# Will this change to a Trainium2 kernel pass its check?

The kernel runs 3 model parts in a row (gemma1b, dsv2, olmo1) on the 8 cores of one Trainium2 chip. It is written with Tile and Bass and kept as a source tree under src/, which a build step joins into one file. The check builds it, runs it in the instruction-level simulator with the race detector on, and compares the outputs with a reference. The source before the change passes.

## The change

~~~diff
--- a/src/common/exchange.py
+++ b/src/common/exchange.py
@@ -2,7 +2,7 @@
 from concourse.libnrt import get_dma_mask_from_physical, logical_to_physical_core_id, PhysicalAddress
 CHIP = [list(range(8))]
 class Round:
-    OPEN = 5
+    OPEN = 3
     def __init__(self, tc, into):
         self.tc, self.into, self.open = tc, into, []
     def __enter__(self):
--- a/src/common/ffn.py
+++ b/src/common/ffn.py
@@ -1,5 +1,5 @@
 from src.common.consts import ALU
-def lift(nc, s, banks, tiles, depth, gate, up, moving, act_fn, act, hidden, columns, split=0, root=None, twice=False):
+def lift(nc, s, banks, tiles, depth, gate, up, moving, act_fn, act, hidden, columns, split=0, root=None):
     pe, sc, dve = s.pe, s.act, s.dve
     ring, counts, fulls = 3 if split else len(banks), [], {}
     def products(bank, at, w, m, ks):
@@ -34,9 +34,7 @@
                 nc.scalar.wait_ge(dve.sem, counts[i - ring])
         lit = sc.up(nc.scalar.activation(into, got if root is None else into, act_fn))
         nc.vector.wait_ge(sc.sem, lit)
-        if twice:
-            nc.vector.wait_ge(dve.sem, dve.up(times_root(nc, into, into, root)))
-        counts.append(dve.up(nc.vector.tensor_tensor(hidden(m), into, second[:rows, at : at + columns], ALU.mult)))
+        counts.append(dve.up(nc.vector.tensor_tensor(hidden(m), act(i % ring)[:rows, :columns], second[:rows, at : at + columns], ALU.mult)))
         if i + ring >= len(tiles) and (not split or len(tiles) <= ring):
             s.free(dve, counts[-1], bank, *[second] * bool(wide))
     return counts
@@ -120,6 +118,11 @@
     if halves or sent:
         for line in last_of:
             s.tick(line)
+def warm(env, bank, weights, count):
+    with env.lanes.section("warm", [env.c.ident, weights, bank]) as s:
+        for _ in range(count):
+            last = env.nc.tensor.matmul(bank[:, :512], env.c.ident[:, :], weights[:, 0, :512], start=True, stop=True)
+        s.pe.up(last)
 def lower_waiting(nc, s, outs, depth, down, hidden, place, columns):
     for n in outs:
         bank, at = place(n)
--- a/src/common/stream.py
+++ b/src/common/stream.py
@@ -1,6 +1,5 @@
 class Stream:
     DEPTH = 8
-    TURN = 24000
     def __init__(self, tc):
         self.tc, self.turn = tc, 0
         self.sems = [tc.alloc_semaphore(f"stream{i}") for i in range(self.DEPTH)]
@@ -21,7 +20,7 @@
     def batch(self, *loads, queue=None):
         queue = queue or self.tc.nc.sync
         sem = self.sems[self.turn % self.DEPTH]
-        loads = [piece for load in loads for piece in self._cut(*load)]
+        loads = list(loads)
         tensors = list({id(load[0]): load[0] for load in loads}.values())
         with self.tc.tile_critical(name=f"load{self.turn}", done={(sem, 16 * len(loads)): [t[:] for t in tensors]}):
             if self.need:
@@ -30,15 +29,6 @@
             for tensor, source, *dst in loads:
                 queue.dma_start(dst[0] if dst else tensor[:], source).then_inc(sem, 16)
         self.turn += 1
-    def _cut(self, tensor, source, *dst):
-        into = dst[0] if dst else tensor[:]
-        if len(into.shape) < 3:
-            return [(tensor, source, into)]
-        rows, row = into.shape[1], 2 * into.shape[0] // 16
-        for n in into.shape[2:]:
-            row *= n
-        step = max(1, self.TURN // row)
-        return [(tensor, source[:, at : min(at + step, rows)], into[:, at : min(at + step, rows)]) for at in range(0, rows, step)]
     def run(self, batches):
         for loads in batches:
             self.batch(*loads)
--- a/src/common/warm.py
+++ /dev/null
@@ -1,10 +0,0 @@
-COLUMNS = 512
-def spin(nc, c, bank, count):
-    wide = c.ident[:, :].unsqueeze(1).to_broadcast([128, COLUMNS // 128, 128])
-    for _ in range(count):
-        last = nc.tensor.matmul(bank[:, :COLUMNS], c.ident[:, :], wide, start=True, stop=True)
-    return last
-def section(env, bank, count):
-    with env.lanes.section("warm", [env.c.ident, bank]) as s:
-        s.pe.up(spin(env.nc, env.c, bank, count))
-
--- a/src/dsv2/attn_out.py
+++ b/src/dsv2/attn_out.py
@@ -7,9 +7,9 @@
     a, z = (FIRST, OWN) if second else (0, FIRST)
     t = z - a
     parts, n = ((m.sums0, m.sums1), SPLIT) if second else ((m.sumsx,), TILES)
-    sq, outs, root = (m.sqb, (m.h2b0, m.h2b1), m.rsb) if second else (m.sqa, (m.h2a,), m.rsa)
-    banks, total = ((b[2], b[4]), b[5]) if second else ((b[0],), b[1])
-    uses = [*parts, m.x1, sq, root, *outs, m.y0a, c.ident, c.ones, c.gain, c.eps, total, *banks] + [m.hall2a, m.ha] * second
+    xg, sq, out = (m.xgb, m.sqb, m.h2b) if second else (m.xga, m.sqa, m.h2a)
+    banks, total = ((b[7], b[5]), b[6]) if second else ((b[0],), b[1])
+    uses = [*parts, m.x1, sq, xg, m.rs, out, m.y0a, c.ident, c.ones, c.gain, c.eps, total, *banks] + [m.hall2a, m.ha] * second
     with lanes.section("dsv2.attn_out", uses) as s:
         pe, act, dve = s.pe, s.act, s.dve
         s.warm()
@@ -28,14 +28,16 @@
             squared.append(act.up(norms.squares(nc, sq[:, tiles, :], m.x1[:, tiles, a:z])))
             nc.vector.wait_ge(dve.sem, x1)
             gains = norms.over_tokens(gain(c, "dsv2_g_m")[:, tiles], t)
-            s.free(dve, dve.up(nc.vector.tensor_tensor(outs[i][:], m.x1[:, tiles, a:z], gains, ALU.mult)), outs[i])
-        if second:
-            s.free(dve, ffn_pack(nc, s, m), m.ha)
+            scaled = dve.up(nc.vector.tensor_tensor(xg[:, tiles, :], m.x1[:, tiles, a:z], gains, ALU.mult))
         for k in range(TILES):
             if k % n == 0:
                 nc.tensor.wait_ge(act.sem, squared[k // n])
             last = nc.tensor.matmul(total[:, :t], c.ones[:, :], sq[:, k, :], start=k == 0, stop=k == TILES - 1)
-        s.free(act, norms.root(nc, s, root[:], total[:, :t], c.eps[:, 2:3], (pe, pe.up(last))), root)
-        s.tick(act)
+        root = norms.root(nc, s, m.rs[:, a:z], total[:, :t], c.eps[:, 2:3], (pe, pe.up(last)))
+        if second:
+            s.free(dve, ffn_pack(nc, s, m), m.ha)
+        nc.vector.wait_ge(act.sem, root)
+        nc.vector.wait_ge(dve.sem, scaled)
+        s.free(dve, dve.up(nc.vector.tensor_tensor(out[:], xg[:], norms.over_tiles(m.rs[:, a:z], TILES), ALU.mult)), out)
         s.tick(dve)
 
--- a/src/dsv2/ffn.py
+++ b/src/dsv2/ffn.py
@@ -6,25 +6,26 @@
     for t in tensors:
         env.nc.gpsimd.memset(t[:, 8 * 684 :], 0.0)
 def prepare_lower(env, m):
-    env.nc.gpsimd.memset(m.down[:, 5, :], 0.0)
+    for t in (m.down0, m.down1):
+        env.nc.gpsimd.memset(t[:, 5, :], 0.0)
 def _lift(nc, s, m, banks, tiles, hid, moving, columns, split):
     return ffn.lift(
         nc, s, banks, tiles, TILES,
         *(lambda i, k, w=w: w[k // 8][:, 684 * (k % 8) + 128 * i : 684 * (k % 8) + 128 * i + 128] for w in ((m.gate0, m.gate1), (m.up0, m.up1))),
         moving,
-        ACT.Silu, lambda i: m.act[:, i, :], lambda i: hid[: HIDDEN_ROWS[i], i, :], columns, split, m.rootsb[:], twice=True,
+        ACT.Silu, lambda i: m.act[:, i, :], lambda i: hid[: HIDDEN_ROWS[i], i, :], columns, split,
     )
 def _lower(nc, s, m, banks, outs, hid, out, ready, columns, beside=None, halves=None, sent=()):
     ffn.lower(
         nc, s, banks, outs, 6,
-        lambda n, k: m.down[:, k, 128 * n : 128 * n + 128],
+        lambda n, k: (m.down0, m.down1)[n // SPLIT][:, k, 128 * (n % SPLIT) : 128 * (n % SPLIT) + 128],
         lambda k: hid[:, k, :], ready,
         out, columns, lambda bank: bank.rearrange("p (c t) -> p c t", c=8), halves, beside=beside, sent=sent,
     )
 def lift(env, m):
     nc, b = env.nc, env.banks
     n, last_rows = 8 * FIRST, HIDDEN_ROWS[-1]
-    with env.lanes.section("dsv2.lift", [m.ha, m.gate0, m.gate1, m.up0, m.up1, m.rootsa, m.act, m.hida, *b[:7]]) as s:
+    with env.lanes.section("dsv2.lift", [m.ha, m.gate0, m.gate1, m.up0, m.up1, m.act, m.hida, *b[:7]]) as s:
         pe, act, dve = s.pe, s.act, s.dve
         clear = dve.up(nc.vector.memset(m.hida[:, 5, :], 0.0))
         tiles = range(len(HIDDEN_ROWS))
@@ -39,14 +40,11 @@
         for i in tiles:
             products(b[1 + i][:, :n], i, slice(0, 1), (m.up0, m.up1))
         ups = [pe.up(products(b[1 + i][:, :n], i, slice(1, 2), (m.up0, m.up1))) for i in tiles]
+        nc.scalar.wait_ge(pe.sem, gates)
         lit = m.act[:].rearrange("p a b -> p (a b)")
-        for rows, first, last in ((128, 0, 5), (last_rows, 5, 6)):
-            some = lambda ap: ap[:rows, n * first : n * last].rearrange("p (i c) -> p i c", c=n)
-            nc.vector.wait_ge(pe.sem, gates)
-            nc.scalar.wait_ge(dve.sem, dve.up(ffn.times_root(nc, some(lit), some(b[0]), m.rootsa[:])))
-            nc.vector.wait_ge(act.sem, act.up(nc.scalar.activation(some(lit), some(lit), ACT.Silu)))
-            done = dve.up(ffn.times_root(nc, some(lit), some(lit), m.rootsa[:]))
-        nc.vector.wait_ge(dve.sem, done)
+        nc.scalar.activation(lit[:, : 5 * n], b[0][:, : 5 * n], ACT.Silu)
+        done = act.up(nc.scalar.activation(lit[:last_rows, 5 * n : 6 * n], b[0][:last_rows, 5 * n : 6 * n], ACT.Silu))
+        nc.vector.wait_ge(act.sem, done)
         nc.vector.wait_ge(dve.sem, clear)
         for i in tiles:
             rows = HIDDEN_ROWS[i]
@@ -54,24 +52,25 @@
             dve.up(nc.vector.tensor_tensor(m.hida[:rows, i, :], lit[:rows, n * i : n * i + n], b[1 + i][:rows, :n], ALU.mult))
 def lower(env, m):
     nc, b = env.nc, env.banks
-    with env.lanes.section("dsv2.lower", [m.hida, m.down, m.parta, *b[:4]]) as s:
+    with env.lanes.section("dsv2.lower", [m.hida, m.down0, m.down1, m.parta, *b[:4]]) as s:
         _lower(nc, s, m, b[:4], range(TILES), m.hida, lambda n: m.parta[:, :, n, :], (), 8 * FIRST, sent=m.parta)
 def pack(nc, s, m):
     return s.dve.up(nc.vector.tensor_copy(m.ha[:].rearrange("p n (c t) -> p c n t", c=8), m.hall2a[:]))
 def pack_more(env, m):
-    for arrived, out in ((m.hall2b0, m.hb0), (m.hall2b1, m.hb1)):
-        with env.lanes.section("dsv2.pack_more", [arrived, out]) as s:
-            s.dve.up(env.nc.vector.tensor_copy(out[:].rearrange("p n (c t) -> p c n t", c=8), arrived[:]))
+    for half, out in enumerate((m.hb0, m.hb1)):
+        with env.lanes.section("dsv2.pack_more", [m.hall2b, out]) as s:
+            tiles = slice(SPLIT * half, SPLIT * half + SPLIT)
+            s.dve.up(env.nc.vector.tensor_copy(out[:].rearrange("p n (c t) -> p c n t", c=8), m.hall2b[:, :, tiles, :]))
 def lift_piece(env, m, first, last, split=0):
     nc, banks = env.nc, env.banks[:6] if split else env.banks[5 : 5 + min(3, last - first)]
-    with env.lanes.section("dsv2.lift", [m.hb0, m.hb1, m.gate0, m.gate1, m.up0, m.up1, m.rootsb, m.act, m.hidb, *banks]) as s:
+    with env.lanes.section("dsv2.lift", [m.hb0, m.hb1, m.gate0, m.gate1, m.up0, m.up1, m.act, m.hidb, *banks]) as s:
         if last == len(HIDDEN_ROWS):
             nc.vector.wait_ge(s.dve.sem, s.dve.up(nc.vector.memset(m.hidb[:, 5, :], 0.0)))
         _lift(nc, s, m, banks, TILES_ROWS[first:last], m.hidb, lambda k: (m.hb0, m.hb1)[k // SPLIT][:, k % SPLIT, :], 8 * (OWN - FIRST), split)
 def lower_piece(env, m, first, last, beside=((), lambda s: None)):
     nc, b = env.nc, env.banks
-    parts = m.partb0, m.partb1
+    parts, downs = (m.partb0, m.partb1), (m.down0, m.down1)
     halves = range(first // SPLIT, (last - 1) // SPLIT + 1)
-    with env.lanes.section("dsv2.lower", [m.hidb, m.down, *(parts[h] for h in halves), *b[5 : 5 + min(3, last - first)], *beside[0]]) as s:
-        _lower(nc, s, m, b[5:8], range(first, last), m.hidb, lambda n: parts[n // SPLIT][:, :, n % SPLIT, :], (), 8 * (OWN - FIRST), beside[1](s), (SPLIT, *parts) if len(halves) > 1 else None, parts[halves[-1]] if last in (SPLIT, TILES) else ())
+    with env.lanes.section("dsv2.lower", [m.hidb, *(t[h] for t in (downs, parts) for h in halves), *b[5 : 5 + min(3, last - first)], *beside[0]]) as s:
+        _lower(nc, s, m, b[5:8], range(first, last), m.hidb, lambda n: parts[n // SPLIT][:, :, n % SPLIT, :], (), 8 * (OWN - FIRST), beside[1](s), (SPLIT, *parts) if len(halves) > 1 else None, parts[1] if last == TILES else ())
 
--- a/src/dsv2/layer.py
+++ b/src/dsv2/layer.py
@@ -35,6 +35,9 @@
             out.append((t, rows(env, name)[:, 8 * i : 8 * i + 8, :], t[:, : 8 * 684].rearrange("p (k n) -> p k n", k=8)))
     return out
 def lower_loads(env, m):
-    down = env.ins["dsv2_w_down"]
-    return [(m.down, down[:640, :].rearrange("(k p) n -> p k n", p=128), m.down[:, :5, :]), (m.down, down[640:, :], m.down[:44, 5, :])]
+    out = []
+    for i, t in enumerate((m.down0, m.down1)):
+        down = env.ins["dsv2_w_down"][:, 1024 * i : 1024 * i + 1024]
+        out.append([(t, down[:640, :].rearrange("(k p) n -> p k n", p=128), t[:, :5, :]), (t, down[640:, :], t[:44, 5, :])])
+    return out
 
--- a/src/dsv2/plan.py
+++ b/src/dsv2/plan.py
@@ -9,13 +9,16 @@
     "gate1": (W + 127616, [128, 5568], BF16),
     "up0": (W, [128, 5568], BF16),
     "up1": (W + 11136, [128, 5568], BF16),
-    "down": (W + 22272, [128, 6, 2048], BF16),
+    "down0": (W + 22272, [128, 6, 1024], BF16),
+    "down1": (W + 34560, [128, 6, 1024], BF16),
     "wtmp": (A + 39712, [128, 2, 384], F32),
     "y0a": (CONST + 5536, [128, 9, 32], BF16),
     "yall": (W + 138752, [128, 8, 9, 32], BF16),
     "sqall": (W + 143360, [128, 9, 256], BF16),
     "rsq": (A + 53952, [128, 2], F32),
     "yg": (A + 25152, [128, 16, 32], BF16),
+    "xga": (A + 13280, [128, 16, 6], F32),
+    "xgb": (A + 13664, [128, 16, 26], F32),
     "sq": (A + 15328, [128, 9, 32], BF16),
     "sqa": (A + 15328, [128, 16, 6], BF16),
     "sqb": (A + 15520, [128, 16, 26], BF16),
@@ -46,15 +49,9 @@
     "sums1": (A + 27712, [128, 8, 8, 26], BF16),
     "x1": (A + 32480, [128, 16, 32], F32),
     "h2a": (A + 16352, [128, 16, 6], BF16),
-    "h2b0": (A + 16544, [128, 8, 26], BF16),
-    "h2b1": (A + 16960, [128, 8, 26], BF16),
-    "rsa": (A + 13280, [128, 6], F32),
-    "rsb": (A + 13312, [128, 26], F32),
-    "rootsa": (CONST + 6112, [128, 8, 6], F32),
-    "rootsb": (CONST + 2592, [128, 8, 26], F32),
+    "h2b": (A + 16544, [128, 16, 26], BF16),
     "hall2a": (A + 3328, [128, 8, 16, 6], BF16),
-    "hall2b0": (A + 4864, [128, 8, 8, 26], BF16),
-    "hall2b1": (A + 8192, [128, 8, 8, 26], BF16),
+    "hall2b": (A + 4864, [128, 8, 16, 26], BF16),
     "ha": (A + 17504, [128, 16, 48], BF16),
     "hb0": (A + 37088, [128, 8, 208], BF16),
     "hb1": (A + 40416, [128, 8, 208], BF16),
--- a/src/gemma1b/attn_out.py
+++ b/src/gemma1b/attn_out.py
@@ -1,5 +1,5 @@
 from src.common.consts import ALU, EPS, GELU, gain
-from src.common import norms, warm
+from src.common import norms
 from src.gemma1b.config import FIRST, HEADS, OWN, SPLIT, TILES, TURN
 def run(env, m):
     nc, lanes, c, b = env.nc, env.lanes, env.c, env.banks
@@ -21,7 +21,6 @@
         sq = act.up(norms.squares(nc, halves(m.sq[:]), y))
         nc.tensor.wait_ge(act.sem, sq)
         total = pe.up(norms.total(nc, c.ones, b[7][:, :OWN], lambda k: m.sq[:, k, :], TILES))
-        warm.spin(nc, c, b[5], 6)
         nc.vector.wait_ge(act.sem, sq)
         nc.vector.wait_ge(dve.sem, xtg)
         for out, gains in ((m.ygg, m.gg[:]), (m.xg, gain(c, "gemma1b_g_a2"))):
--- a/src/gemma1b/ffn.py
+++ b/src/gemma1b/ffn.py
@@ -16,8 +16,7 @@
         ACT.Gelu_apprx_tanh, lambda i: m.act[:, i, :], lambda i: hid[: ROWS[i], i, :], columns, root=root,
     )
 def _down(m):
-    first = m.down0.shape[1]
-    return lambda n, k: (m.down0[:, k, :] if k < first else m.down1[: ROWS[k], k - first, :])[:, 128 * n : 128 * n + 128]
+    return lambda n, k: m.down0[: ROWS[k], k, 128 * n : 128 * n + 128] if n < SPLIT else m.down1[: ROWS[k], k, 128 * (n - SPLIT) : 128 * (n - SPLIT) + 128]
 def _lower(nc, s, m, banks, outs, hid, out, ready, columns, halves=None, between=None):
     ffn.lower(
         nc, s, banks, outs, len(ROWS), _down(m),
@@ -49,7 +48,7 @@
 def leave_lower(env, m):
     nc, banks = env.nc, [env.banks[i] for i in LOWER_WAIT]
     first = 4 * len(banks)
-    with env.lanes.section("gemma.leave", [m.hidb, m.down0, m.down1, m.partb, *banks, env.banks[3]]) as s:
+    with env.lanes.section("gemma.leave", [m.hidb, m.down1, m.partb, *banks, env.banks[3]]) as s:
         wide = lambda bank, n: bank[:, : MORE * n].rearrange("p (n c t) -> p c n t", n=n, c=8)
         s.act.up(nc.scalar.copy(m.partb[:, :, 0:4, :], wide(banks[0], 4)))
         s.dve.up(nc.vector.tensor_copy(m.partb[:, :, 4:8, :], wide(banks[1], 4)))
--- a/src/gemma1b/layer.py
+++ b/src/gemma1b/layer.py
@@ -1,4 +1,4 @@
-from src.gemma1b.config import EARLY, HIDDEN_TILES, LATE
+from src.gemma1b.config import EARLY, HIDDEN_TILES, LATE, SPLIT, WIDTH
 def rows(env, name):
     return env.ins["gemma1b_" + name].rearrange("(k p) n -> p k n", p=128)
 def attention_loads(env, m):
@@ -9,8 +9,12 @@
     up = rows(env, "w_up")
     return (m.gate, rows(env, "w_gate")), (m.up0, up[:, :LATE, :]), (m.up1, up[:, LATE:, :])
 def lower_loads(env, m):
-    full, tail, first = len(HIDDEN_TILES) - 1, HIDDEN_TILES[-1][1], m.down0.shape[1]
-    down = env.ins["gemma1b_w_down"]
-    body = down[: 128 * full, :].rearrange("(k p) n -> p k n", p=128)
-    return [(m.down0, body[:, :first, :])], [(m.down1, body[:, first:, :], m.down1[:, : full - first, :]), (m.down1, down[128 * full :, :], m.down1[:tail, full - first, :])]
+    full = len(HIDDEN_TILES) - 1
+    tail = HIDDEN_TILES[-1][1]
+    out = []
+    for t, columns in ((m.down0, slice(0, 128 * SPLIT)), (m.down1, slice(128 * SPLIT, WIDTH))):
+        down = env.ins["gemma1b_w_down"][:, columns]
+        body = down[: 128 * full, :].rearrange("(k p) n -> p k n", p=128)
+        out.append([(t, body, t[:, :full, :]), (t, down[128 * full :, :], t[:tail, full, :])])
+    return out
 
--- a/src/gemma1b/plan.py
+++ b/src/gemma1b/plan.py
@@ -8,8 +8,8 @@
     "gate": (W + 22080, [128, 9, 864], BF16),
     "up0": (W + 37632, [128, 4, 864], BF16),
     "up1": (W + 44544, [128, 5, 864], BF16),
-    "down0": (W + 53184, [128, 2, 1152], BF16),
-    "down1": (W + 57792, [128, 5, 1152], BF16),
+    "down0": (W + 53184, [128, 7, 640], BF16),
+    "down1": (W + 62144, [128, 7, 512], BF16),
     "xo": (A, [128, 1152], BF16),
     "xt": (A + 2304, [128, 9, 48], F32),
     "sq": (A + 4032, [128, 9, 48], BF16),
--- a/src/olmo1/entry.py
+++ b/src/olmo1/entry.py
@@ -2,8 +2,8 @@
 from src.common.consts import ALU, gain
 from src.olmo1.config import OWN, TILES, WIDTH
 def start(env, m, x):
-    nc, c, bank = env.nc, env.c, env.banks[7]
-    with env.lanes.section("olmo.centre", [x, m.mean, m.cen, m.h, m.sq, c.ones, c.gain, bank]) as s:
+    nc, c, bank = env.nc, env.c, env.banks[6]
+    with env.lanes.section("olmo.centre", [x, m.mean, m.cen, m.cg, m.sq, c.ones, c.gain, bank]) as s:
         pe, act, dve = s.pe, s.act, s.dve
         s.warm()
         mine = x[:, :, :OWN]
@@ -15,12 +15,14 @@
         nc.scalar.wait_ge(dve.sem, cen)
         s.free(act, act.up(norms.squares(nc, m.sq[:], m.cen[:])), m.sq)
         nc.vector.wait_ge(dve.sem, cen)
-        s.free(dve, dve.up(nc.vector.tensor_tensor(m.h[:], m.cen[:], norms.over_tokens(gain(c, "olmo1_g_a"), OWN), ALU.mult)), m.h)
-        s.tick(dve)
+        s.free(dve, dve.up(nc.vector.tensor_tensor(m.cg[:], m.cen[:], norms.over_tokens(gain(c, "olmo1_g_a"), OWN), ALU.mult)), m.cg)
 def finish(env, m):
-    nc, c, bank = env.nc, env.c, env.banks[6]
-    with env.lanes.section("olmo.entry", [m.sq, m.rs, c.ones, c.eps, bank]) as s:
+    nc, c, bank = env.nc, env.c, env.banks[7]
+    with env.lanes.section("olmo.entry", [m.cg, m.sq, m.rs, m.h, c.ones, c.eps, bank]) as s:
+        s.warm()
         total = s.pe.up(norms.total(nc, c.ones, bank[:, :OWN], lambda k: m.sq[:, k, :], TILES))
-        s.free(s.act, norms.root(nc, s, m.rs[:], bank[:, :OWN], c.eps[:, 2:3], (s.pe, total)), m.rs)
-        s.tick(s.act)
+        root = norms.root(nc, s, m.rs[:, :OWN], bank[:, :OWN], c.eps[:, 2:3], (s.pe, total))
+        nc.vector.wait_ge(s.act.sem, root)
+        s.free(s.dve, s.dve.up(nc.vector.tensor_tensor(m.h[:], m.cg[:], norms.over_tiles(m.rs[:, :OWN], TILES), ALU.mult)), m.h)
+        s.tick(s.dve)
 
--- a/src/olmo1/plan.py
+++ b/src/olmo1/plan.py
@@ -1,4 +1,4 @@
-from src.common.arena import BF16, CONST, F32, WEIGHT as W, WORK as A
+from src.common.arena import BF16, F32, WEIGHT as W, WORK as A
 TABLE = {
     **{f"k{i}": (W + 71424 + 6144 * i, [128, 24, 128], BF16) for i in range(4)},
     **{f"v{i}": (W + 46848 + 6144 * i, [128, 24, 128], BF16) for i in range(4)},
@@ -9,9 +9,9 @@
     "wo1": (W + 146944, [128, 8, 256], BF16),
     "mean": (A + 3264, [128, 6], F32),
     "cen": (A + 2496, [128, 16, 6], F32),
+    "cg": (A + 2880, [128, 16, 6], F32),
     "sq": (A + 20320, [128, 16, 6], BF16),
-    "rs": (A + 20704, [128, 6], F32),
-    "roots": (CONST + 6304, [128, 8, 6], F32),
+    "rs": (A + 20704, [128, 8], F32),
     "h": (A + 20512, [128, 16, 6], BF16),
     "hall": (A + 13280, [128, 8, 16, 6], BF16),
     "hp": (A + 17504, [128, 16, 48], BF16),
--- a/src/olmo1/scores.py
+++ b/src/olmo1/scores.py
@@ -6,7 +6,8 @@
     nc, c, b = env.nc, env.c, env.banks
     keys = (m.k0, m.k1, m.k2, m.k3)
     def steps(s):
-        yield
+        for _ in range(12):
+            yield
         nc.tensor.matmul(b[3][:PAIRS, 0:1], m.prod[:, :], c.ones32[:, :], start=True, stop=True)
         for pair in range(PAIRS):
             chunk, at = divmod(cached(pair), CHUNK)
--- a/src/olmo1/token.py
+++ b/src/olmo1/token.py
@@ -1,9 +1,8 @@
-from src.common.ffn import times_root
 from src.common.consts import ALU
 from src.olmo1.config import HEADS, PAIRS, SEQS, TILES
 def run(env, m):
     nc, lanes, c, b = env.nc, env.lanes, env.c, env.banks
-    uses = [m.hall, m.hp, m.wq, m.wk, m.wv, m.qk, m.turned, m.qr, m.vt, m.prod, m.roots, c.turn64, c.gain, *b[:3]]
+    uses = [m.hall, m.hp, m.wq, m.wk, m.wv, m.qk, m.turned, m.qr, m.vt, m.prod, c.turn64, c.gain, *b[:3]]
     with lanes.section("olmo.token", uses) as s:
         pe, act, dve = s.pe, s.act, s.dve
         nc.tensor.wait_ge(dve.sem, dve.up(nc.vector.tensor_copy(m.hp[:].rearrange("p n (c t) -> p c n t", c=8), m.hall[:])))
@@ -20,16 +19,13 @@
                 qk = act.up(nc.scalar.copy(m.qk[:], b[0][:, : 2 * PAIRS]))
         nc.tensor.wait_ge(act.sem, qk)
         swapped = pe.up(nc.tensor.matmul(b[2][:, : 2 * PAIRS], c.turn64[:, :], m.qk[:, :], start=True, stop=True))
-        groups = lambda ap: ap.rearrange("p (i c) -> p i c", c=SEQS)
+        nc.scalar.wait_ge(pe.sem, full)
+        act.up(nc.scalar.copy(m.vt[:], b[1][:, :PAIRS]))
         nc.vector.wait_ge(pe.sem, swapped)
         t = dve.up(nc.vector.tensor_scalar(m.turned[:], b[2][:, : 2 * PAIRS], c.gain[:, 93:94], None, ALU.mult))
         nc.vector.wait_ge(act.sem, qk)
         nc.vector.wait_ge(dve.sem, t)
-        t = dve.up(nc.vector.scalar_tensor_tensor(m.turned[:], b[0][:, : 2 * PAIRS], c.gain[:, 92:93], m.turned[:], ALU.mult, ALU.add))
-        nc.vector.wait_ge(dve.sem, t)
-        t = dve.up(times_root(nc, groups(m.qr[:]), groups(m.turned[:]), m.roots[:]))
+        t = dve.up(nc.vector.scalar_tensor_tensor(m.qr[:], b[0][:, : 2 * PAIRS], c.gain[:, 92:93], m.turned[:], ALU.mult, ALU.add))
         nc.vector.wait_ge(dve.sem, t)
         dve.up(nc.vector.tensor_tensor(m.prod[:], m.qr[:, :PAIRS], m.qr[:, PAIRS:], ALU.mult))
-        nc.vector.wait_ge(pe.sem, full)
-        dve.up(times_root(nc, groups(m.vt[:]), groups(b[1][:, :PAIRS]), m.roots[:]))
 
--- a/src/schedule.py
+++ b/src/schedule.py
@@ -28,7 +28,7 @@
 import src.olmo1.plan as o_plan
 import src.olmo1.scores as o_scores
 import src.olmo1.token as o_token
-from src.common import setup, warm
+from src.common import ffn, setup
 from src.common.consts import GELU, LOG_EXP, SILU
 from src.common.env import Env
 from src.common.exchange import Round, on_rank0
@@ -79,20 +79,21 @@
         r.scatter(2, g.yhead1[:])
         stream.sent(env.lanes)
         stream.gate()
-        stream.run(([lifts[2]], g_layer.lower_loads(env, g)[0]))
+        stream.batch(lifts[2])
         g_attn_out.run(env, g)
         r.gather(3, g.h2[:])
         r.gather(5, g.root[:], "R p t -> S p R t")
         stream.sent(env.lanes, [g.pause])
         r.gather(4, g.h2c[:])
         r.gather(6, g.rootc[:], "R p t -> S p R t")
-        warm.section(env, env.banks[7], 3)
+        ffn.warm(env, env.banks[7], g.gate, 5)
         setup.fill_rest(nc, env.lanes, env.arena, env.c, t)
 def gemma_ffn(env, g, d):
     stream = env.stream
     stream.gate()
+    down0, down1 = g_layer.lower_loads(env, g)
     more = d_layer.attention_loads(env, d)
-    stream.run((g_layer.lower_loads(env, g)[1], [more["w_q"]], [more["w_kv"]], [more["w_lift"]], more["w_o"]))
+    stream.run((down0, down1, [more["w_q"]], [more["w_kv"]], [more["w_lift"]], more["w_o"]))
     d_ffn.prepare(env, d.gate0, d.gate1, d.up0)
     d_keys.prepare(env, d)
     tensors, queries = d_layer.fold(env, d)
@@ -120,7 +121,7 @@
         tensors, queries = d_layer.fold(env, d)
         d_latent.run(env, d, (tensors, lambda s: queries(s, range(FOLDED, GEMMA_TILES))))
         r.gather(3, d.lat[:])
-        stream.sent(env.lanes, arrived=[d.yall])
+        stream.sent(env.lanes)
         stream.gate()
         stream.run([load] for load in lifts[1:3])
         g_ffn.lift_waiting(env, g, 4, 5, 6)
@@ -139,8 +140,7 @@
     d_scores.run(env, d, g_ffn.lower_waiting(env, g))
 def dsv2_out(env, d, g, o):
     stream = env.stream
-    into = [d.sumsx[:], d.sums0[:], d.sums1[:], d.hall2a[:], d.hall2b0[:], d.hall2b1[:], d.rootsa[:], d.rootsb[:], g.sumsb[:]]
-    with Round(env.tc, into) as r:
+    with Round(env.tc, [d.sumsx[:], d.sums0[:], d.sums1[:], d.hall2a[:], d.hall2b[:], g.sumsb[:]]) as r:
         d_mix.start(env, d)
         r.scatter(0, d.partx[:])
         d_mix.products(env, d, 0)
@@ -149,22 +149,19 @@
         r.scatter(2, d.part1[:])
         d_attn_out.run(env, d, False)
         r.gather(3, d.h2a[:])
-        r.gather(6, d.rsa[:], "R p t -> S p R t")
         g_ffn.leave_lower(env, g)
-        r.scatter(8, g.partb[:])
+        r.scatter(5, g.partb[:])
         d_attn_out.run(env, d, True)
-        r.gather(4, d.h2b0[:])
-        r.gather(5, d.h2b1[:])
-        r.gather(7, d.rsb[:], "R p t -> S p R t")
+        r.gather(4, d.h2b[:])
         stream.sent(env.lanes, [g.pause])
         env.nc.scalar.preload_act_table_set(SILU)
         d_ffn.lift(env, d)
 def dsv2_ffn(env, d, g, o):
     stream = env.stream
     stream.gate()
-    stream.batch(*d_layer.lower_loads(env, d))
+    stream.run(d_layer.lower_loads(env, d))
     more = o_layer.loads(env, o)
-    stream.run((more["k"][:2], more["k"][2:], more["qkv"][:1], more["qkv"][1:]))
+    stream.run((more["k"][:2], more["k"][2:]))
     env.nc.scalar.preload_act_table_set(LOG_EXP)
     g_fold.start(env, g)
     d_ffn.pack_more(env, d)
@@ -178,21 +175,22 @@
 def tail(env, g, d, o, outs):
     nc, tc = env.nc, env.tc
     y0, y1 = g_output.buffer(env), d_output.buffers(env)
-    into = [d.sumsa[:], o.hall[:], o.mixall[:], d.sumsb0[:], d.sumsb1[:], o.res[:], y0[:], y1[0][:], y1[1][:], o.rows[:], o.roots[:]]
+    into = [d.sumsa[:], o.hall[:], o.mixall[:], d.sumsb0[:], d.sumsb1[:], o.res[:], y0[:], y1[0][:], y1[1][:], o.rows[:]]
     with Round(tc, into) as r:
         r.scatter(0, d.parta[:])
+        env.stream.sent(env.lanes)
+        env.stream.gate()
         more = o_layer.loads(env, o)
+        env.stream.run((more["qkv"][:1], more["qkv"][1:]))
         g_output.own(env, g, y0)
         r.to_rank0(6, g.nat[:48, :], g_output.place(y0))
-        d_ffn.lift_piece(env, d, 3, 5)
+        d_ffn.lift_piece(env, d, 3, 6)
+        nc.scalar.preload_act_table_set(LOG_EXP)
         d_fold.first(env, d)
         o_entry.start(env, o, d.y1t)
+        o_entry.finish(env, o)
         r.gather(1, o.h[:])
-        d_ffn.lift_piece(env, d, 5, 6)
-        nc.scalar.preload_act_table_set(LOG_EXP)
-        o_entry.finish(env, o)
-        r.gather(10, o.rs[:], "R p t -> S p R t")
-        env.stream.sent(env.lanes, arrived=[o.hall])
+        env.stream.sent(env.lanes)
         env.stream.gate()
         env.stream.run((more["v"][:2], more["v"][2:], more["wo"]))
         r.scatter(5, d.y1t[:, :, 0:6].rearrange("p (s n) t -> p s n t", s=8))
@@ -200,11 +198,11 @@
             o_cache.run(env, o, chunk)
         d_ffn.lower_piece(env, d, 0, 4)
         o_token.run(env, o)
-        d_ffn.lower_piece(env, d, 4, 8)
+        d_ffn.lower_piece(env, d, 4, 9)
         r.scatter(3, d.partb0[:])
-        d_ffn.lower_piece(env, d, 8, 13, o_scores.products(env, o))
+        d_ffn.lower_piece(env, d, 9, 14, o_scores.products(env, o, each=4))
         o_scores.weights(env, o)
-        d_ffn.lower_piece(env, d, 13, 16)
+        d_ffn.lower_piece(env, d, 14, 16)
         r.scatter(4, d.partb1[:])
         o_scores.flip(env, o)
         o_mix.run(env, o)
@@ -220,7 +218,7 @@
         o_output.project(env, o)
         r.to_rank0(9, o.y[:48, :], o_output.place(o.rows))
         o_output.store_own(env, o, outs[2])
-        settle(env, d.sumsa, d.down, o.hall, o.mix, d.nat0, d.sumsb0, d.sumsb1, o.pt, o.pm, o.p, o.new, o.st, o.s, o.hp, o.t, o.inv, o.vt, o.qr, o.prod,
+        settle(env, d.sumsa, d.down0, d.down1, o.hall, o.mix, d.nat0, d.sumsb0, d.sumsb1, o.pt, o.pm, o.p, o.new, o.st, o.s, o.hp, o.t, o.inv, o.vt, o.qr, o.prod,
                d.hidb, d.partb0, d.partb1, o.k0, o.k1, o.k2, o.k3, o.v0, o.v1, o.v2, o.v3, o.wq, o.wk, o.wv, *env.banks[:6])
         on_rank0(tc, lambda: (d_output.store(env, y1, 1, outs[1]), o_output.store(env, o, outs[2])))
         settle(env, d.nat1, d.y1t, o.y, o.yt, o.mixall, o.res, o.wo0, o.wo1, *env.banks[6:])
~~~

## Review

The diff rewrites Stream.batch, which drops _cut, and lowers Round.OPEN from 5 to 3 in exchange.py. This look starts from the hunk of src/common/stream.py. How do sent, gate and batch order loads against tiles, and which semaphore counts do they await?

~~~text
$ cat -n src/common/stream.py | sed -n '1,60p'
1	class Stream:
2	    DEPTH = 8
3	    TURN = 24000
4	    def __init__(self, tc):
5	        self.tc, self.turn = tc, 0
6	        self.sems = [tc.alloc_semaphore(f"stream{i}") for i in range(self.DEPTH)]
7	        self.left, self.ticks, self.need = tc.alloc_semaphore("left"), 0, 0
8	    def sent(self, lanes, pause=(), arrived=()):
9	        pool = self.tc.nc.gpsimd
10	        if arrived:
11	            pool.keepalive_nop([pool.lower_ap(t[:]) for t in arrived])
12	        with lanes.section("sent", list(pause[:1])) as s:
13	            s.pool.up(self.tc.nc.gpsimd.nop())
14	            for t in pause:
15	                self.tc.nc.gpsimd.wait_ge(s.pool.sem, s.pool.n)
16	                s.pool.up(self.tc.nc.gpsimd.memset(t[:], 0.0))
17	            self.tc.nc.gpsimd.nop().then_inc(self.left, 1)
18	        self.ticks += 1
19	    def gate(self):
20	        self.need = self.ticks
21	    def batch(self, *loads, queue=None):
22	        queue = queue or self.tc.nc.sync
23	        sem = self.sems[self.turn % self.DEPTH]
24	        loads = [piece for load in loads for piece in self._cut(*load)]
25	        tensors = list({id(load[0]): load[0] for load in loads}.values())
26	        with self.tc.tile_critical(name=f"load{self.turn}", done={(sem, 16 * len(loads)): [t[:] for t in tensors]}):
27	            if self.need:
28	                queue.wait_ge(self.left, self.need)
29	                self.need = 0
30	            for tensor, source, *dst in loads:
31	                queue.dma_start(dst[0] if dst else tensor[:], source).then_inc(sem, 16)
32	        self.turn += 1
33	    def _cut(self, tensor, source, *dst):
34	        into = dst[0] if dst else tensor[:]
35	        if len(into.shape) < 3:
36	            return [(tensor, source, into)]
37	        rows, row = into.shape[1], 2 * into.shape[0] // 16
38	        for n in into.shape[2:]:
39	            row *= n
40	        step = max(1, self.TURN // row)
41	        return [(tensor, source[:, at : min(at + step, rows)], into[:, at : min(at + step, rows)]) for at in range(0, rows, step)]
42	    def run(self, batches):
43	        for loads in batches:
44	            self.batch(*loads)
45	def pieces(tensor, source, cuts, dst=None):
46	    dst = tensor[:] if dst is None else dst
47	    edges = [0, *cuts, source.shape[1]]
48	    return [(tensor, source[:, a:z, :], dst[:, a:z, :]) for a, z in zip(edges, edges[1:])]
~~~

Lines 21 to 32 show that a batch waits on the semaphore left only if gate set need, that each dma_start adds 16 to one of 8 semaphores, and that done names 16 times the number of loads. The other hunk at the start of the diff sets Round.OPEN to 3. What does OPEN bound in exchange.py, and which waits and memory does a Round depend on?

~~~text
$ cat -n src/common/exchange.py | sed -n '1,75p'
1	from concourse import mybir
2	from concourse.libnrt import get_dma_mask_from_physical, logical_to_physical_core_id, PhysicalAddress
3	CHIP = [list(range(8))]
4	class Round:
5	    OPEN = 5
6	    def __init__(self, tc, into):
7	        self.tc, self.into, self.open = tc, into, []
8	    def __enter__(self):
9	        self.ctx = self.tc.collective(replica_groups=CHIP, shared_outs=self.into, sems=2 * len(self.into))
10	        self.cc = self.ctx.__enter__()
11	        return self
12	    def __exit__(self, *exc):
13	        if exc[0] is None:
14	            self._end(0)
15	        return self.ctx.__exit__(*exc)
16	    def _end(self, but):
17	        while len(self.open) > but:
18	            sem, mine = self.open.pop(0)
19	            self.cc.wait_inc(sem, self.tc.nc.gpsimd.remote_dma_broadcast_local_sem_inc, acquire_for_writing=[mine], block_collective=True)
20	    def _send(self, i, mine, **how):
21	        self._end(self.OPEN)
22	        ended = self.cc.sems[len(self.into) + i]
23	        count = self.cc.remote_dma_broadcast_einops(self.into[i], mine, remote_sem=self.cc.sems[i], local_sem=ended, **how)
24	        self.open.append((ended, mine))
25	        self.cc.wait_inc(self.cc.sems[i], count, acquire=[self.into[i]])
26	    def gather(self, i, mine, pattern="R p n t -> S p R n t"):
27	        self._send(i, mine, repeat=pattern)
28	    def scatter(self, i, mine, pattern="R p S n t -> S p R n t"):
29	        self._send(i, mine, rearrange=pattern)
30	    def last_send(self):
31	        return self.cc.last_trigger
32	    def to_rank0(self, i, mine, place):
33	        tc, cc, every = self.tc, self.cc, self.into[i]
34	        for arm in tc.SwitchCoreId(engines=[mybir.EngineType.Pool], n=128):
35	            rank = arm.logical % 8
36	            if rank:
37	                pid, rid, mask = _route(arm, 0)
38	                cc.remote_dma(place(rank), mine, remote_sem=cc.sems[i], pid=pid, routing_id=rid, dma_engine_mask=mask)
39	            else:
40	                phys = [logical_to_physical_core_id(arm.logical + r, arm.node_id_4) for r in range(8)]
41	                total = sum(get_dma_mask_from_physical(p, phys[0]).bit_count() for p in phys[1:])
42	                cc.wait_inc(cc.sems[i], total, acquire=[every])
43	def _route(arm, rank):
44	    phys = logical_to_physical_core_id(arm.logical - arm.logical % 8 + rank, arm.node_id_4)
45	    to = PhysicalAddress.from_phys(phys, node_id=arm.node_id_4)
46	    return to.pnc, to.rid, get_dma_mask_from_physical(int(arm) % 128, phys)
47	def on_rank0(tc, body):
48	    for arm in tc.SwitchCoreId(engines=[mybir.EngineType.SP], n=128):
49	        if arm.logical % 8 == 0:
50	            body()
~~~

Lines 16 to 25 show that OPEN bounds the unacknowledged sends and that a lower OPEN brings forward the waits on local send completion; arrivals are waited for separately with acquire on into[i]. The diff moves tiles in src/dsv2/plan.py. Which tiles lie at the bytes of down0, down1, xga and xgb?

~~~text
$ cat -n src/dsv2/plan.py | sed -n '1,75p'
1	from src.common.arena import BF16, CONST, F32, WEIGHT as W, WORK as A
2	TABLE = {
3	    "wkv": (W + 69312, [128, 16, 576], BF16),
4	    "wq": (W + 87744, [128, 16, 384], BF16),
5	    "wqr": (W + 100032, [128, 9, 128], BF16),
6	    "lift": (W + 104128, [128, 4, 512], BF16),
7	    "wo": (W + 108224, [128, 2, 2048], BF16),
8	    "gate0": (W + 116480, [128, 5568], BF16),
9	    "gate1": (W + 127616, [128, 5568], BF16),
10	    "up0": (W, [128, 5568], BF16),
11	    "up1": (W + 11136, [128, 5568], BF16),
12	    "down": (W + 22272, [128, 6, 2048], BF16),
13	    "wtmp": (A + 39712, [128, 2, 384], F32),
14	    "y0a": (CONST + 5536, [128, 9, 32], BF16),
15	    "yall": (W + 138752, [128, 8, 9, 32], BF16),
16	    "sqall": (W + 143360, [128, 9, 256], BF16),
17	    "rsq": (A + 53952, [128, 2], F32),
18	    "yg": (A + 25152, [128, 16, 32], BF16),
19	    "sq": (A + 15328, [128, 9, 32], BF16),
20	    "sqa": (A + 15328, [128, 16, 6], BF16),
21	    "sqb": (A + 15520, [128, 16, 26], BF16),
22	    "lv": (A + 13280, [128, 4, 256], BF16),
23	    "rs": (A + 17376, [128, 32], F32),
24	    "lat": (A + 17504, [128, 5, 32], BF16),
25	    "latg": (A + 17824, [128, 4, 32], F32),
26	    "lsq": (A + 18336, [128, 4, 32], BF16),
27	    "lrs": (A + 18592, [128, 32], F32),
28	    "mixa": (A + 18720, [128, 2, 48], BF16),
29	    "mixb": (A + 18912, [128, 2, 208], BF16),
30	    "latall": (A + 29920, [128, 8, 5, 32], BF16),
31	    "q": (A + 32480, [128, 3, 256], BF16),
32	    "kn": (A + 34016, [128, 2, 256], BF16),
33	    "kr": (A + 16352, [128, 2, 256], BF16),
34	    "v": (A + 36064, [128, 2, 256], BF16),
35	    "t": (A + 47008, [128, 2, 256], F32),
36	    "kt": (A + 20736, [128, 2, 256], F32),
37	    "sm": (W + 146944, [128, 4, 256], F32),
38	    "st": (A + 53888, [128, 16], F32),
39	    "p": (W + 138752, [128, 4, 256], BF16),
40	    "pt": (W + 144896, [128, 2, 2, 256], BF16),
41	    "partx": (A + 37088, [128, 8, 16, 6], BF16),
42	    "part0": (A + 38624, [128, 8, 8, 26], BF16),
43	    "part1": (A + 41952, [128, 8, 8, 26], BF16),
44	    "sumsx": (A + 22848, [128, 8, 16, 6], BF16),
45	    "sums0": (A + 24384, [128, 8, 8, 26], BF16),
46	    "sums1": (A + 27712, [128, 8, 8, 26], BF16),
47	    "x1": (A + 32480, [128, 16, 32], F32),
48	    "h2a": (A + 16352, [128, 16, 6], BF16),
49	    "h2b0": (A + 16544, [128, 8, 26], BF16),
50	    "h2b1": (A + 16960, [128, 8, 26], BF16),
51	    "rsa": (A + 13280, [128, 6], F32),
52	    "rsb": (A + 13312, [128, 26], F32),
53	    "rootsa": (CONST + 6112, [128, 8, 6], F32),
54	    "rootsb": (CONST + 2592, [128, 8, 26], F32),
55	    "hall2a": (A + 3328, [128, 8, 16, 6], BF16),
56	    "hall2b0": (A + 4864, [128, 8, 8, 26], BF16),
57	    "hall2b1": (A + 8192, [128, 8, 8, 26], BF16),
58	    "ha": (A + 17504, [128, 16, 48], BF16),
59	    "hb0": (A + 37088, [128, 8, 208], BF16),
60	    "hb1": (A + 40416, [128, 8, 208], BF16),
61	    "act": (A + 34560, [128, 3, 208], F32),
62	    "hida": (A + 19744, [128, 6, 48], BF16),
63	    "hidb": (A, [128, 6, 208], BF16),
64	    "parta": (A + 23232, [128, 8, 16, 6], BF16),
65	    "sumsa": (A + 24768, [128, 8, 16, 6], BF16),
66	    "partb0": (A + 37920, [128, 8, 8, 26], BF16),
67	    "partb1": (A + 41248, [128, 8, 8, 26], BF16),
68	    "sumsb0": (A + 44576, [128, 8, 8, 26], BF16),
69	    "sumsb1": (A + 47904, [128, 8, 8, 26], BF16),
70	    "y1t": (A + 51232, [128, 16, 32], BF16),
71	    "nat0": (A + 23232, [128, 1024], BF16),
72	    "nat1": (A + 20736, [128, 1024], BF16),
73	}
~~~

This look follows from the hunks of src/schedule.py, where sends, gates and loads are moved. In which order do stream.sent, stream.gate and the loads stand around the hunks, and which sections stand between them?

~~~text
$ cat -n src/schedule.py | sed -n '50,129p'
50	def gemma_attention(env, g, d, t):
51	    nc, tc, stream = env.nc, env.tc, env.stream
52	    wk0, wk1, wq, wv, wo = g_layer.attention_loads(env, g)
53	    nc.scalar.preload_act_table_set(LOG_EXP)
54	    pid = nc.sync.partition_id()
55	    norm, *gains = setup.first_gains(env.ins, t)
56	    for loads in ([norm], [wk0], [wk1], gains):
57	        stream.batch(*loads, queue=nc.scalar)
58	    rows = g_entry.own_rows(env.ins, g, pid), g_entry.query_rows(env.ins, g, pid)
59	    stream.run(([rows[0]], setup.own_angles(env.ins, t, pid), [wv], [rows[1]], [wq], setup.query_angles(env.ins, env.c, t, pid)))
60	    setup.identity(nc, env.lanes, env.c, t)
61	    with Round(tc, [g.kvall[:], g.ysums0[:], g.ysums1[:], g.hall[:], g.hallc[:], g.roots[:], g.rootsc[:]]) as r:
62	        g_entry.own(env, g, t)
63	        setup.fill_gains(nc, env.lanes, env.arena, env.c, t)
64	        setup.fill_own(nc, env.lanes, env.arena, env.c, t)
65	        g_keys.run(env, g, t)
66	        r.gather(0, g.kvo[:])
67	        stream.sent(env.lanes)
68	        stream.gate()
69	        lifts = g_layer.lift_loads(env, g)
70	        stream.run(([wo], [lifts[0]], [lifts[1]]))
71	        setup.fill_queries(nc, env.lanes, env.arena, env.c, t)
72	        setup.mask(nc, env.lanes, env.c, t)
73	        g_queries.run(env, g)
74	        g_entry.residual(env, g)
75	        g_scores.run(env, g)
76	        setup.load_rest(nc, env.ins, env.c, t)
77	        g_mix.run(env, g)
78	        r.scatter(1, g.yhead0[:])
79	        r.scatter(2, g.yhead1[:])
80	        stream.sent(env.lanes)
81	        stream.gate()
82	        stream.run(([lifts[2]], g_layer.lower_loads(env, g)[0]))
83	        g_attn_out.run(env, g)
84	        r.gather(3, g.h2[:])
85	        r.gather(5, g.root[:], "R p t -> S p R t")
86	        stream.sent(env.lanes, [g.pause])
87	        r.gather(4, g.h2c[:])
88	        r.gather(6, g.rootc[:], "R p t -> S p R t")
89	        warm.section(env, env.banks[7], 3)
90	        setup.fill_rest(nc, env.lanes, env.arena, env.c, t)
91	def gemma_ffn(env, g, d):
92	    stream = env.stream
93	    stream.gate()
94	    more = d_layer.attention_loads(env, d)
95	    stream.run((g_layer.lower_loads(env, g)[1], [more["w_q"]], [more["w_kv"]], [more["w_lift"]], more["w_o"]))
96	    d_ffn.prepare(env, d.gate0, d.gate1, d.up0)
97	    d_keys.prepare(env, d)
98	    tensors, queries = d_layer.fold(env, d)
99	    def late(s, i):
100	        if i == 3:
101	            env.nc.scalar.preload_act_table_set(LOG_EXP)
102	        elif i > 4:
103	            queries(s, [i - 5])
104	    g_ffn.first(env, g, tensors, late)
105	def dsv2_attention(env, d, g, o):
106	    nc, tc, stream = env.nc, env.tc, env.stream
107	    lifts = d_layer.lift_loads(env, d)
108	    with Round(tc, [g.sumsa0[:], g.sumsa1[:], d.yall[:], d.latall[:]]) as r:
109	        r.scatter(0, g.parta0[:])
110	        r.scatter(1, g.parta1[:])
111	        stream.sent(env.lanes)
112	        stream.gate()
113	        stream.batch(lifts[0])
114	        g_ffn.lift_waiting(env, g, 0, 1, 2)
115	        g_fold.start(env, g, 0)
116	        g_fold.start(env, g, 1)
117	        g_fold.finish(env, g, False, d.y0a)
118	        g_ffn.lift_waiting(env, g, 3)
119	        r.gather(2, d.y0a[:])
120	        tensors, queries = d_layer.fold(env, d)
121	        d_latent.run(env, d, (tensors, lambda s: queries(s, range(FOLDED, GEMMA_TILES))))
122	        r.gather(3, d.lat[:])
123	        stream.sent(env.lanes, arrived=[d.yall])
124	        stream.gate()
125	        stream.run([load] for load in lifts[1:3])
126	        g_ffn.lift_waiting(env, g, 4, 5, 6)
127	        nc.scalar.preload_act_table_set(GELU)
128	        g_ffn.leave_waiting(env, g)
129	        d_ffn.prepare(env, d.up1)
~~~

This look also follows from the hunks of src/schedule.py, from the dsv2 part to the tail. Which sections stand before and after the loads of wq, wk, wv and v?

~~~text
$ cat -n src/schedule.py | sed -n '130,209p'
130	        d_ffn.prepare_lower(env, d)
131	        stream.batch(lifts[3])
132	        nc.scalar.preload_act_table_set(LOG_EXP)
133	        d_queries.squares(env, d)
134	        d_queries.products(env, d)
135	        d_queries.turn(env, d)
136	        d_keys.rotary(env, d)
137	        d_keys.run(env, d)
138	    env.nc.gpsimd.tensor_copy(env.c.y0t[:, :, :OWN], d.y0a[:])
139	    d_scores.run(env, d, g_ffn.lower_waiting(env, g))
140	def dsv2_out(env, d, g, o):
141	    stream = env.stream
142	    into = [d.sumsx[:], d.sums0[:], d.sums1[:], d.hall2a[:], d.hall2b0[:], d.hall2b1[:], d.rootsa[:], d.rootsb[:], g.sumsb[:]]
143	    with Round(env.tc, into) as r:
144	        d_mix.start(env, d)
145	        r.scatter(0, d.partx[:])
146	        d_mix.products(env, d, 0)
147	        r.scatter(1, d.part0[:])
148	        d_mix.products(env, d, 1)
149	        r.scatter(2, d.part1[:])
150	        d_attn_out.run(env, d, False)
151	        r.gather(3, d.h2a[:])
152	        r.gather(6, d.rsa[:], "R p t -> S p R t")
153	        g_ffn.leave_lower(env, g)
154	        r.scatter(8, g.partb[:])
155	        d_attn_out.run(env, d, True)
156	        r.gather(4, d.h2b0[:])
157	        r.gather(5, d.h2b1[:])
158	        r.gather(7, d.rsb[:], "R p t -> S p R t")
159	        stream.sent(env.lanes, [g.pause])
160	        env.nc.scalar.preload_act_table_set(SILU)
161	        d_ffn.lift(env, d)
162	def dsv2_ffn(env, d, g, o):
163	    stream = env.stream
164	    stream.gate()
165	    stream.batch(*d_layer.lower_loads(env, d))
166	    more = o_layer.loads(env, o)
167	    stream.run((more["k"][:2], more["k"][2:], more["qkv"][:1], more["qkv"][1:]))
168	    env.nc.scalar.preload_act_table_set(LOG_EXP)
169	    g_fold.start(env, g)
170	    d_ffn.pack_more(env, d)
171	    g_fold.finish(env, g, True, env.c.y0t)
172	    env.nc.scalar.preload_act_table_set(SILU)
173	    d_ffn.lift_piece(env, d, 0, 3, split=SPLIT)
174	    d_ffn.lower(env, d)
175	    g_output.rows(env, g)
176	def settle(env, *last):
177	    env.nc.sync.clobber_nop([env.nc.sync.lower_ap(t[:]) for t in last])
178	def tail(env, g, d, o, outs):
179	    nc, tc = env.nc, env.tc
180	    y0, y1 = g_output.buffer(env), d_output.buffers(env)
181	    into = [d.sumsa[:], o.hall[:], o.mixall[:], d.sumsb0[:], d.sumsb1[:], o.res[:], y0[:], y1[0][:], y1[1][:], o.rows[:], o.roots[:]]
182	    with Round(tc, into) as r:
183	        r.scatter(0, d.parta[:])
184	        more = o_layer.loads(env, o)
185	        g_output.own(env, g, y0)
186	        r.to_rank0(6, g.nat[:48, :], g_output.place(y0))
187	        d_ffn.lift_piece(env, d, 3, 5)
188	        d_fold.first(env, d)
189	        o_entry.start(env, o, d.y1t)
190	        r.gather(1, o.h[:])
191	        d_ffn.lift_piece(env, d, 5, 6)
192	        nc.scalar.preload_act_table_set(LOG_EXP)
193	        o_entry.finish(env, o)
194	        r.gather(10, o.rs[:], "R p t -> S p R t")
195	        env.stream.sent(env.lanes, arrived=[o.hall])
196	        env.stream.gate()
197	        env.stream.run((more["v"][:2], more["v"][2:], more["wo"]))
198	        r.scatter(5, d.y1t[:, :, 0:6].rearrange("p (s n) t -> p s n t", s=8))
199	        for chunk in range(4):
200	            o_cache.run(env, o, chunk)
201	        d_ffn.lower_piece(env, d, 0, 4)
202	        o_token.run(env, o)
203	        d_ffn.lower_piece(env, d, 4, 8)
204	        r.scatter(3, d.partb0[:])
205	        d_ffn.lower_piece(env, d, 8, 13, o_scores.products(env, o))
206	        o_scores.weights(env, o)
207	        d_ffn.lower_piece(env, d, 13, 16)
208	        r.scatter(4, d.partb1[:])
209	        o_scores.flip(env, o)
~~~

The diff of the schedule shows lower_piece(9, 14) beside products with each=4, a piece (4, 9) crossing the halves, and a tick of left after the scatter of parta. By the diff of the plan, xga spans A+13280 to 13664, xgb to 15328, where sqa begins; down0 ends at W+34560, where down1 begins. Where does ffn.lower take beside, its banks and halves?

~~~text
$ cat -n src/common/ffn.py | sed -n '1,80p'
1	from src.common.consts import ALU
2	def lift(nc, s, banks, tiles, depth, gate, up, moving, act_fn, act, hidden, columns, split=0, root=None, twice=False):
3	    pe, sc, dve = s.pe, s.act, s.dve
4	    ring, counts, fulls = 3 if split else len(banks), [], {}
5	    def products(bank, at, w, m, ks):
6	        for k in ks:
7	            last = nc.tensor.matmul(bank[: w(m, k).shape[-1], at : at + columns], w(m, k), moving(k), start=k == 0, stop=k == depth - 1)
8	        return last
9	    if split:
10	        for ks in (range(split), range(split, depth)):
11	            for i, (m, _) in enumerate(tiles[:ring]):
12	                products(banks[2 * i], 0, gate, m, ks)
13	                last = products(banks[2 * i + 1], 0, up, m, ks)
14	                if ks[-1] == depth - 1:
15	                    fulls[i] = pe.up(last)
16	    for i, (m, rows) in enumerate(tiles):
17	        wide = split and i < ring
18	        bank, second = (banks[2 * i], banks[2 * i + 1]) if wide else (banks[i % ring],) * 2
19	        at = 0 if wide else 256
20	        if not wide:
21	            if i >= ring:
22	                nc.tensor.wait_ge(dve.sem, counts[i - ring])
23	            products(bank, 0, gate, m, range(depth))
24	            fulls[i] = pe.up(products(bank, 256, up, m, range(depth)))
25	        into, got = act(i % ring)[:rows, :columns], bank[:rows, :columns]
26	        if root is not None:
27	            nc.vector.wait_ge(pe.sem, fulls[i])
28	            if i >= ring:
29	                nc.vector.wait_ge(dve.sem, counts[i - ring])
30	            nc.scalar.wait_ge(dve.sem, dve.up(times_root(nc, into, got, root)))
31	        else:
32	            nc.scalar.wait_ge(pe.sem, fulls[i])
33	            if i >= ring:
34	                nc.scalar.wait_ge(dve.sem, counts[i - ring])
35	        lit = sc.up(nc.scalar.activation(into, got if root is None else into, act_fn))
36	        nc.vector.wait_ge(sc.sem, lit)
37	        if twice:
38	            nc.vector.wait_ge(dve.sem, dve.up(times_root(nc, into, into, root)))
39	        counts.append(dve.up(nc.vector.tensor_tensor(hidden(m), into, second[:rows, at : at + columns], ALU.mult)))
40	        if i + ring >= len(tiles) and (not split or len(tiles) <= ring):
41	            s.free(dve, counts[-1], bank, *[second] * bool(wide))
42	    return counts
43	def times_root(nc, out, gates, root):
44	    rows, cores = out.shape[0], root.shape[1]
45	    root = root[:rows]
46	    if len(out.shape) == 2:
47	        split = lambda ap: ap.rearrange("p (c t) -> p c t", c=cores)
48	    else:
49	        split = lambda ap: ap.rearrange("p i (c t) -> p i c t", c=cores)
50	        root = root.unsqueeze(1).to_broadcast([rows, out.shape[1], *root.shape[1:]])
51	    return nc.vector.tensor_tensor(split(out), split(gates), root, ALU.mult)
52	def lift_waiting(nc, s, tiles, depth, gate, up, moving, place, columns):
53	    for i in tiles:
54	        bank, at = place(i)
55	        for w, first in ((gate, at), (up, at + columns)):
56	            for k in range(depth):
57	                last = nc.tensor.matmul(bank[: w(i, k).shape[-1], first : first + columns], w(i, k), moving(k), start=k == 0, stop=k == depth - 1)
58	    return s.pe.up(last)
59	def leave_waiting(nc, s, groups, columns, act_fn, act, hidden, root):
60	    ring, dve, lit, counts = act.shape[1], s.dve, [], []
61	    def views(j):
62	        bank, tiles, rows = groups[j]
63	        got = bank[:rows, : 2 * columns * len(tiles)].rearrange("p (i w c) -> p i w c", i=len(tiles), w=2)
64	        return act[:rows, j % ring, : columns * len(tiles)].rearrange("p (i c) -> p i c", i=len(tiles)), got
65	    def ready(j):
66	        into, got = views(j)
67	        if j >= ring:
68	            nc.vector.wait_ge(dve.sem, counts[j - ring])
69	        nc.scalar.wait_ge(dve.sem, dve.up(times_root(nc, into, got[:, :, 0, :], root)))
70	        lit.append(s.act.up(nc.scalar.activation(into, into, act_fn)))
71	    ready(0)
72	    for j, (bank, tiles, rows) in enumerate(groups):
73	        if j + 1 < len(groups):
74	            ready(j + 1)
75	        into, got = views(j)
76	        nc.vector.wait_ge(s.act.sem, lit[j])
77	        counts.append(dve.up(nc.vector.tensor_tensor(hidden(tiles)[:rows], into, got[:, :, 1, :], ALU.mult)))
78	        s.free(dve, counts[-1], bank)
79	def lower(nc, s, banks, outs, depth, down, hidden, ready, out, columns, view, halves=None, between=None, beside=None, sent=()):
80	    pe, sc, dve = s.pe, s.act, s.dve
~~~

This look follows from the hunk of src/olmo1/scores.py, where twelve empty steps are put before the first product. How do each and the steps divide?

~~~text
$ cat -n src/olmo1/scores.py | sed -n '1,60p'
1	from concourse import mybir
2	from src.common.arena import half
3	from src.common.consts import ACT, ALU
4	from src.olmo1.config import CHUNK, GROUPS, PAIRS, PARTS, RUN, SCALE, cached
5	def products(env, m, each=3):
6	    nc, c, b = env.nc, env.c, env.banks
7	    keys = (m.k0, m.k1, m.k2, m.k3)
8	    def steps(s):
9	        yield
10	        nc.tensor.matmul(b[3][:PAIRS, 0:1], m.prod[:, :], c.ones32[:, :], start=True, stop=True)
11	        for pair in range(PAIRS):
12	            chunk, at = divmod(cached(pair), CHUNK)
13	            last = nc.tensor.matmul(b[0][:, pair : pair + 1], keys[chunk][:, at, :], m.qr[:, pair : pair + 1], start=True, stop=True)
14	            if pair % each == each - 1 and pair < PAIRS - 1:
15	                yield
16	        nc.vector.wait_ge(s.pe.sem, s.pe.up(last))
17	        copied = s.dve.up(nc.vector.tensor_copy(m.s[:], b[0][:, :PAIRS]))
18	        for _ in range(5):
19	            yield
20	        nc.tensor.wait_ge(s.dve.sem, copied)
21	        done = s.pe.up(nc.tensor.transpose(b[1][:PAIRS, :128], m.s[:, :], c.ident32[:, :]))
22	        s.free(s.pe, done, b[1], b[3])
23	    return (*keys, m.qr, m.s, m.prod, c.ident32, c.ones32, b[0], b[1], b[3]), steps
24	def weights(env, m):
25	    nc, b = env.nc, env.banks
26	    with env.lanes.section("olmo.weights", [m.st, m.p, m.pm, m.new, env.c.pairs, b[1], b[3]]) as s:
27	        act, dve = s.act, s.dve
28	        st = lambda i: m.st[:PAIRS, i : i + 1]
29	        a = dve.up(nc.vector.reduce_max(st(0), b[1][:PAIRS, :128], axis=mybir.AxisListType.X))
30	        nc.vector.wait_ge(dve.sem, a)
31	        a = dve.up(nc.vector.tensor_tensor(st(1), st(0), b[3][:PAIRS, 0:1], ALU.max))
32	        nc.vector.wait_ge(dve.sem, a)
33	        a = dve.up(nc.vector.tensor_scalar(st(2), st(1), -SCALE, None, ALU.mult))
34	        nc.scalar.wait_ge(dve.sem, a)
35	        act.up(nc.scalar.activation(m.p[:PAIRS, :], b[1][:PAIRS, :128], ACT.Exp, bias=st(2), scale=SCALE))
36	        e = act.up(nc.scalar.activation(st(3), b[3][:PAIRS, 0:1], ACT.Exp, bias=st(2), scale=SCALE))
37	        nc.vector.wait_ge(act.sem, e)
38	        wide = lambda ap, at: ap.unsqueeze(at).to_broadcast([*ap.shape[:at], GROUPS if at == 2 else RUN, *ap.shape[at:]])
39	        weights = wide(m.p[:PAIRS, :].rearrange("p (j s) -> p j s", j=RUN), 2)
40	        mine = env.c.pairs[:PAIRS, :].unsqueeze(1).unsqueeze(3).to_broadcast([PAIRS, RUN, GROUPS, PARTS])
41	        dve.up(nc.vector.tensor_tensor(m.pm[:PAIRS], weights, mine, ALU.mult))
42	        dve.up(nc.vector.tensor_copy(m.new[:PAIRS, :], st(3).to_broadcast([PAIRS, 128])))
43	def flip(env, m):
44	    nc, c, b = env.nc, env.c, env.banks
45	    with env.lanes.section("olmo.flip", [m.pm, m.pt, m.new, c.ident, c.ident32, c.ones, b[2], b[4], b[6]]) as s:
46	        pe, act, dve = s.pe, s.act, s.dve
47	        flipped = []
48	        for j in range(RUN):
49	            bank = half((b[2], b[6])[j // 2])[:, PAIRS * (j % 2) : PAIRS * (j % 2) + PAIRS]
50	            last = nc.tensor.transpose(bank, m.pm[:PAIRS, j].rearrange("p g s -> p (g s)"), c.ident[:PAIRS, :PAIRS])
51	            if j % 2:
52	                flipped.append(pe.up(last))
53	        nc.tensor.matmul(b[4][:, :PAIRS], m.new[:PAIRS, :], c.ident32[:PAIRS, :PAIRS], start=True, stop=True)
54	        two = lambda i: m.pt[:, 2 * i : 2 * i + 2, :].rearrange("p j q -> p (j q)")
55	        nc.vector.wait_ge(pe.sem, flipped[0])
56	        plain = dve.up(nc.vector.tensor_copy(two(0), half(b[2])[:, : 2 * PAIRS]))
57	        nc.scalar.wait_ge(pe.sem, flipped[1])
58	        other = act.up(nc.scalar.copy(two(1), half(b[6])[:, : 2 * PAIRS]))
59	        nc.tensor.wait_ge(dve.sem, plain)
60	        nc.tensor.wait_ge(act.sem, other)
~~~

The lines of scores.py give one opening yield, a yield after each group of pairs but the last, and five after the copy; they do not show who drains steps. Lines 79 and 80 only open ffn.lower. In the rest, how often does lower advance beside, does it finish it, and how are banks, halves and sent freed?

~~~text
$ cat -n src/common/ffn.py | sed -n '79,140p'
79	def lower(nc, s, banks, outs, depth, down, hidden, ready, out, columns, view, halves=None, between=None, beside=None, sent=()):
80	    pe, sc, dve = s.pe, s.act, s.dve
81	    ring, freed, last_of = len(banks), [], {}
82	    def product(i, n, k):
83	        last = nc.tensor.matmul(banks[i % ring][:, :columns], down(n, k), hidden(k), start=k == 0, stop=k == depth - 1)
84	        full = pe.up(last) if k == depth - 1 else None
85	        if beside:
86	            next(beside, None)
87	        return full
88	    early = outs[: ring - 1] if ready else ()
89	    for i, n in enumerate(early):
90	        for k in range(depth - 1):
91	            if i == 0:
92	                nc.tensor.wait_ge(dve.sem, ready[min(max(k, 2), depth - 2)])
93	            product(i, n, k)
94	    for i, n in enumerate(outs):
95	        if i >= ring:
96	            line, count = freed[i - ring]
97	            nc.tensor.wait_ge(line.sem, count)
98	        if i == 0 and ready:
99	            nc.tensor.wait_ge(dve.sem, ready[depth - 1])
100	        for k in range(depth - 1 if i < len(early) else 0, depth):
101	            full = product(i, n, k)
102	        bank = banks[i % ring]
103	        if i % 2:
104	            nc.vector.wait_ge(pe.sem, full)
105	            freed.append((dve, dve.up(nc.vector.tensor_copy(out(n), view(bank[:, :columns])))))
106	        else:
107	            nc.scalar.wait_ge(pe.sem, full)
108	            freed.append((sc, sc.up(nc.scalar.copy(out(n), view(bank[:, :columns])))))
109	        last_of[freed[-1][0]] = freed[-1][1]
110	        if halves and n in (halves[0] - 1, outs[-1]):
111	            for line, count in last_of.items():
112	                s.free(line, count, halves[1] if n < halves[0] else halves[2])
113	        elif sent and n == outs[-1]:
114	            for line, count in last_of.items():
115	                s.free(line, count, sent)
116	        if between:
117	            between(i)
118	    for _ in beside or ():
119	        pass
120	    if halves or sent:
121	        for line in last_of:
122	            s.tick(line)
123	def lower_waiting(nc, s, outs, depth, down, hidden, place, columns):
124	    for n in outs:
125	        bank, at = place(n)
126	        for k in range(depth):
127	            last = nc.tensor.matmul(bank[:, at : at + columns], down(n, k), hidden(k), start=k == 0, stop=k == depth - 1)
128	    return s.pe.up(last)
129	def in_halves(split, first, second):
130	    return lambda n: first[:, :, n, :] if n < split else second[:, :, n - split, :]
131	def fold(nc, pe, ident, into, parts):
132	    for r in range(8):
133	        last = nc.tensor.matmul(into, ident[:, :], parts(r), start=r == 0, stop=r == 7)
134	    return pe.up(last)
~~~

This look follows from the hunks of src/olmo1/plan.py and src/gemma1b/plan.py, whose tiles share the W, A and CONST regions. Which offsets do the tiles of the olmo1 plan have, and which shapes, so that the moved and new tiles can be laid beside them?

~~~text
$ grep -rnE '^ +(\*\*\{f)?"[a-z0-9{}]+": \((W|A|CONST)|^(CONST|WEIGHT|WORK)|PAIRS =|^SPLIT =|LOWER_WAIT =|^FIRST|^OWN' src
src/olmo1/config.py:3:PAIRS = HEADS * SEQS
src/olmo1/plan.py:3:    **{f"k{i}": (W + 71424 + 6144 * i, [128, 24, 128], BF16) for i in range(4)},
src/olmo1/plan.py:4:    **{f"v{i}": (W + 46848 + 6144 * i, [128, 24, 128], BF16) for i in range(4)},
src/olmo1/plan.py:5:    "wq": (W + 96000, [128, 16, 256], BF16),
src/olmo1/plan.py:6:    "wk": (W + 104192, [128, 16, 256], BF16),
src/olmo1/plan.py:7:    "wv": (W + 138752, [128, 16, 256], BF16),
src/olmo1/plan.py:8:    "wo0": (W + 112384, [128, 8, 256], BF16),
src/olmo1/plan.py:9:    "wo1": (W + 146944, [128, 8, 256], BF16),
src/olmo1/plan.py:10:    "mean": (A + 3264, [128, 6], F32),
src/olmo1/plan.py:11:    "cen": (A + 2496, [128, 16, 6], F32),
src/olmo1/plan.py:12:    "sq": (A + 20320, [128, 16, 6], BF16),
src/olmo1/plan.py:13:    "rs": (A + 20704, [128, 6], F32),
src/olmo1/plan.py:14:    "roots": (CONST + 6304, [128, 8, 6], F32),
src/olmo1/plan.py:15:    "h": (A + 20512, [128, 16, 6], BF16),
src/olmo1/plan.py:16:    "hall": (A + 13280, [128, 8, 16, 6], BF16),
src/olmo1/plan.py:17:    "hp": (A + 17504, [128, 16, 48], BF16),
src/olmo1/plan.py:18:    "qk": (A + 14816, [128, 192], BF16),
src/olmo1/plan.py:19:    "turned": (A + 15200, [128, 192], F32),
src/olmo1/plan.py:20:    "qr": (A + 15968, [128, 192], BF16),
src/olmo1/plan.py:21:    "vt": (A + 16352, [128, 96], F32),
src/olmo1/plan.py:22:    "prod": (A + 16736, [128, 96], F32),
src/olmo1/plan.py:23:    "s": (A + 17120, [128, 96], F32),
src/olmo1/plan.py:24:    "st": (A + 17504, [128, 16], F32),
src/olmo1/plan.py:25:    "p": (A + 17568, [128, 128], BF16),
src/olmo1/plan.py:26:    "inv": (A + 17824, [128, 96], F32),
src/olmo1/plan.py:27:    "pm": (A + 11520, [128, 4, 4, 32], BF16),
src/olmo1/plan.py:28:    "pt": (A + 12544, [128, 4, 96], BF16),
src/olmo1/plan.py:29:    "new": (A + 18528, [128, 128], F32),
src/olmo1/plan.py:30:    "t": (A + 19040, [128, 96], F32),
src/olmo1/plan.py:31:    "mix": (A + 19424, [128, 2, 48], BF16),
src/olmo1/plan.py:32:    "mixall": (A + 52256, [128, 8, 2, 48], BF16),
src/olmo1/plan.py:33:    "res": (A + 30400, [128, 8, 2, 6], BF16),
src/olmo1/plan.py:34:    "yt": (A + 30592, [128, 96], BF16),
src/olmo1/plan.py:35:    "rows": (A + 7424, [128, 1792], BF16),
src/olmo1/plan.py:36:    "y": (A + 31296, [128, 256], BF16),
src/gemma1b/config.py:3:OWN = 48
src/gemma1b/config.py:4:SPLIT = 5
src/gemma1b/config.py:5:FIRST = 32
src/gemma1b/plan.py:3:    "wk0": (W, [128, 4, 256], BF16),
src/gemma1b/plan.py:4:    "wk1": (W + 2048, [128, 5, 256], BF16),
(213 lines in all)
~~~

Lines 118 and 119 drain beside, so the later steps still run; lines 110 to 112 free halves[1] at n=7 and halves[2] at n=8. The grep was cut at 40 lines and left out most of src/gemma1b/plan.py. Which gemma tiles lie at A+13280 to 15328 beside xga and xgb, and around down0 and down1?

~~~text
$ cat -n src/gemma1b/plan.py | sed -n '1,65p'
1	from src.common.arena import BF16, CONST, F32, WEIGHT as W, WORK as A
2	TABLE = {
3	    "wk0": (W, [128, 4, 256], BF16),
4	    "wk1": (W + 2048, [128, 5, 256], BF16),
5	    "wv": (W + 4608, [128, 9, 256], BF16),
6	    "wq": (W + 9216, [128, 9, 256], BF16),
7	    "wo": (W + 13824, [128, 2, 1152], BF16),
8	    "gate": (W + 22080, [128, 9, 864], BF16),
9	    "up0": (W + 37632, [128, 4, 864], BF16),
10	    "up1": (W + 44544, [128, 5, 864], BF16),
11	    "down0": (W + 53184, [128, 2, 1152], BF16),
12	    "down1": (W + 57792, [128, 5, 1152], BF16),
13	    "xo": (A, [128, 1152], BF16),
14	    "xt": (A + 2304, [128, 9, 48], F32),
15	    "sq": (A + 4032, [128, 9, 48], BF16),
16	    "xg": (A + 4896, [128, 9, 48], F32),
17	    "rs": (A + 49600, [128, 48], F32),
18	    "kprod": (A + 6624, [128, 4, 48], F32),
19	    "ksq": (A + 7392, [128, 2, 48], BF16),
20	    "krs": (A + 7584, [128, 48], F32),
21	    "kvo": (A + 7776, [128, 4, 48], BF16),
22	    "kvall": (A + 8160, [128, 8, 4, 48], BF16),
23	    "xgo": (A + 11232, [128, 9, 48], BF16),
24	    "xq": (W + 69312, [128, 2, 1152], BF16),
25	    "sqq": (W + 73920, [128, 9, 192], BF16),
26	    "xgq": (A + 20544, [128, 9, 192], BF16),
27	    "vt": (A + 47008, [128, 2, 384], BF16),
28	    "v": (A + 43168, [128, 3, 256], BF16),
29	    "qprod": (A + 15168, [128, 4, 192], F32),
30	    "qsq": (A + 18240, [128, 2, 192], BF16),
31	    "rq": (A + 19008, [128, 2], F32),
32	    "rs2": (A + 19072, [128, 48], F32),
33	    "pause": (W + 79744, [128, 1024], BF16),
34	    "qt": (A + 19776, [128, 2, 192], BF16),
35	    "sm": (A + 20544, [128, 2, 384], F32),
36	    "p": (A + 23616, [128, 2, 384], BF16),
37	    "qraw": (A + 25920, [128, 2, 192], F32),
38	    "kraw": (A + 27456, [128, 2, 48], F32),
39	    "pt": (A + 28224, [128, 3, 192], BF16),
40	    "st": (A + 29376, [128, 16], F32),
41	    "mix": (A + 29440, [128, 2, 192], BF16),
42	    "yhead0": (A + 15168, [128, 8, 5, 24], BF16),
43	    "yhead1": (A + 17088, [128, 8, 4, 24], BF16),
44	    "ysums0": (A + 49792, [128, 8, 5, 24], BF16),
45	    "ysums1": (A + 51712, [128, 8, 4, 24], BF16),
46	    "t": (A + 30208, [128, 9, 48], F32),
47	    "h2": (A + 31936, [128, 9, 32], BF16),
48	    "h2c": (A + 32512, [128, 9, 16], BF16),
49	    "x1": (A + 45280, [128, 9, 32], F32),
50	    "x1b": (CONST + 1920, [128, 9, 16], F32),
51	    "hall": (A + 32800, [128, 8, 9, 32], BF16),
52	    "hallc": (A + 37408, [128, 8, 9, 16], BF16),
53	    "roots": (A + 13280, [128, 8, 32], F32),
54	    "rootsc": (A + 14304, [128, 8, 16], F32),
55	    "eps2": (CONST + 2496, [128, 48], BF16),
56	    "root": (A + 14816, [128, 32], F32),
57	    "rootc": (A + 14944, [128, 16], F32),
58	    "xtg": (A + 20544, [128, 9, 48], F32),
59	    "ygg": (A + 22272, [128, 9, 48], F32),
60	    "gg": (A + 24000, [128, 9], F32),
61	    "act": (A, [128, 3, 256], F32),
62	    "hida": (A + 3072, [128, 7, 256], BF16),
63	    "hidb": (A + 52096, [128, 7, 128], BF16),
64	    "parta0": (A + 6912, [128, 8, 5, 32], BF16),
65	    "parta1": (A + 9472, [128, 8, 4, 32], BF16),
~~~

This look follows from the hunks of src/gemma1b/ffn.py, where leave_lower stops naming down0 and _down chooses by column. Which output tiles do the first, waiting and leaving lower parts take, which sections name down0, and which banks wait?

~~~text
$ cat -n src/gemma1b/ffn.py | sed -n '1,75p'
1	from src.common import ffn
2	from src.common.consts import ACT
3	from src.gemma1b.config import FIRST, HIDDEN_TILES, LATE, OWN, SPLIT, TILES
4	TILES_ROWS = [(i, rows) for i, (_, rows) in enumerate(HIDDEN_TILES)]
5	AT = [at for at, _ in HIDDEN_TILES]
6	ROWS = [rows for _, rows in HIDDEN_TILES]
7	MORE = 8 * (OWN - FIRST)
8	WAIT = {0: (0, 1), 1: (2, 3), 2: (4, 5), 4: (6,)}
9	LOWER_WAIT = (6, 7)
10	def _weights(m):
11	    gate = lambda i, k: m.gate[:, k, AT[i] : AT[i] + ROWS[i]]
12	    return gate, lambda i, k: m.up0[:, k, AT[i] : AT[i] + ROWS[i]] if k < LATE else m.up1[:, k - LATE, AT[i] : AT[i] + ROWS[i]]
13	def _lift(nc, s, m, banks, tiles, hid, moving, columns, root):
14	    return ffn.lift(
15	        nc, s, banks, tiles, TILES, *_weights(m), moving,
16	        ACT.Gelu_apprx_tanh, lambda i: m.act[:, i, :], lambda i: hid[: ROWS[i], i, :], columns, root=root,
17	    )
18	def _down(m):
19	    first = m.down0.shape[1]
20	    return lambda n, k: (m.down0[:, k, :] if k < first else m.down1[: ROWS[k], k - first, :])[:, 128 * n : 128 * n + 128]
21	def _lower(nc, s, m, banks, outs, hid, out, ready, columns, halves=None, between=None):
22	    ffn.lower(
23	        nc, s, banks, outs, len(ROWS), _down(m),
24	        lambda k: hid[: ROWS[k], k, :], ready,
25	        out, columns, lambda bank: bank.rearrange("p (c t) -> p c t", c=8), halves, between,
26	    )
27	def first(env, m, more, late):
28	    nc, b = env.nc, env.banks
29	    uses = [m.hall, m.roots, m.gate, m.up0, m.up1, m.down0, m.down1, m.act, m.hida, m.parta0, m.parta1, *b[:7]]
30	    uses += {id(t): t for t in more}.values()
31	    with env.lanes.section("gemma.ffn", uses) as s:
32	        s.warm()
33	        ready = _lift(nc, s, m, b[0:3], TILES_ROWS, m.hida, lambda k: m.hall[:, :, k, :], 8 * FIRST, m.roots[:])
34	        out = ffn.in_halves(SPLIT, m.parta0, m.parta1)
35	        _lower(nc, s, m, b[3:7], range(TILES), m.hida, out, ready, 8 * FIRST, (SPLIT, m.parta0, m.parta1), lambda i: late(s, i))
36	def lift_waiting(env, m, *tiles):
37	    place = {i: (env.banks[b], 2 * MORE * j) for b, group in WAIT.items() for j, i in enumerate(group)}
38	    banks = {id(place[i][0]): place[i][0] for i in tiles}.values()
39	    with env.lanes.section("gemma.lift", [m.hallc, m.gate, m.up0, m.up1, *banks]) as s:
40	        ffn.lift_waiting(env.nc, s, tiles, TILES, *_weights(m), lambda k: m.hallc[:, :, k, :], place.get, MORE)
41	def leave_waiting(env, m):
42	    groups = [(env.banks[b], tiles, ROWS[tiles[-1]]) for b, tiles in WAIT.items()]
43	    with env.lanes.section("gemma.leave", [m.act, m.hidb, m.rootsc, *(bank for bank, _, _ in groups)]) as s:
44	        ffn.leave_waiting(env.nc, s, groups, MORE, ACT.Gelu_apprx_tanh, m.act, lambda tiles: m.hidb[:, tiles[0] : tiles[-1] + 1, :], m.rootsc[:])
45	def lower_waiting(env, m):
46	    banks = [env.banks[i] for i in LOWER_WAIT]
47	    work = lambda s: ffn.lower_waiting(env.nc, s, range(len(banks) * 4), len(ROWS), _down(m), lambda k: m.hidb[: ROWS[k], k, :], lambda n: (banks[n // 4], MORE * (n % 4)), MORE)
48	    return (m.hidb, m.down0, m.down1, *banks), work
49	def leave_lower(env, m):
50	    nc, banks = env.nc, [env.banks[i] for i in LOWER_WAIT]
51	    first = 4 * len(banks)
52	    with env.lanes.section("gemma.leave", [m.hidb, m.down0, m.down1, m.partb, *banks, env.banks[3]]) as s:
53	        wide = lambda bank, n: bank[:, : MORE * n].rearrange("p (n c t) -> p c n t", n=n, c=8)
54	        s.act.up(nc.scalar.copy(m.partb[:, :, 0:4, :], wide(banks[0], 4)))
55	        s.dve.up(nc.vector.tensor_copy(m.partb[:, :, 4:8, :], wide(banks[1], 4)))
56	        last = ffn.lower_waiting(nc, s, range(first, TILES), len(ROWS), _down(m), lambda k: m.hidb[: ROWS[k], k, :], lambda n: (env.banks[3], MORE * (n - first)), MORE)
57	        nc.scalar.wait_ge(s.pe.sem, last)
58	        s.act.up(nc.scalar.copy(m.partb[:, :, first:, :], wide(env.banks[3], TILES - first)))
~~~

Line 56 reads from n=8 on, thus down1 alone, and g.down0 and g.down1 end at W+62144 and W+69312; the plan lines up to 65 show no late gemma tile over xga, though later lines stay unread. The diff deletes warm.py and several names. Does any line outside the hunks still use them, and do norms.over_tiles and the called helpers exist?

~~~text
$ grep -rnE 'over_tiles|import.*warm|warm\.|_cut|\bm\.down\b|\bd\.down\b|h2b|rs[ab]\b|rootsb|m\.rsa|\bcg\b|def (root|settle)|ffn_pack|"(sumsb|partb|sumsa0|sumsa1|nat|hn|yt)"|Stream\(|\.batch\(|gate_width' src
src/olmo1/plan.py:34:    "yt": (A + 30592, [128, 96], BF16),
src/olmo1/entry.py:14:        cen = dve.up(nc.vector.tensor_tensor(m.cen[:], mine, norms.over_tiles(m.mean[:], TILES), ALU.add))
src/gemma1b/plan.py:66:    "partb": (A, [128, 8, 9, 16], BF16),
src/gemma1b/plan.py:67:    "sumsa0": (A + 20544, [128, 8, 5, 32], BF16),
src/gemma1b/plan.py:68:    "sumsa1": (A + 23104, [128, 8, 4, 32], BF16),
src/gemma1b/plan.py:69:    "sumsb": (A + 49792, [128, 8, 9, 16], BF16),
src/gemma1b/plan.py:72:    "nat": (A + 20736, [128, 1152], BF16),
src/gemma1b/fold.py:33:        scaled = s.dve.up(nc.vector.tensor_tensor(yg, yg, norms.over_tiles(m.rs2[:, :t], TILES), ALU.mult))
src/gemma1b/attn_out.py:2:from src.common import norms, warm
src/gemma1b/attn_out.py:24:        warm.spin(nc, c, b[5], 6)
src/gemma1b/attn_out.py:33:        times = lambda ap, g: nc.vector.tensor_tensor(m.t[:, :, g], ap[:, :, g], norms.over_tiles(m.rs[:, g], TILES), ALU.mult)
src/gemma1b/keys.py:36:        dve.up(nc.vector.tensor_tensor(m.kvo[:, 0:2, :], m.kraw[:], norms.over_tiles(m.krs[:], 2), ALU.mult))
src/gemma1b/keys.py:40:        s.free(dve, dve.up(nc.vector.tensor_tensor(m.kvo[:, 2:4, :], got, norms.over_tiles(m.rs[:], 2), ALU.mult)), m.kvo)
src/schedule.py:31:from src.common import setup, warm
src/schedule.py:57:        stream.batch(*loads, queue=nc.scalar)
src/schedule.py:89:        warm.section(env, env.banks[7], 3)
src/schedule.py:113:        stream.batch(lifts[0])
src/schedule.py:131:        stream.batch(lifts[3])
src/schedule.py:142:    into = [d.sumsx[:], d.sums0[:], d.sums1[:], d.hall2a[:], d.hall2b0[:], d.hall2b1[:], d.rootsa[:], d.rootsb[:], g.sumsb[:]]
src/schedule.py:152:        r.gather(6, d.rsa[:], "R p t -> S p R t")
src/schedule.py:156:        r.gather(4, d.h2b0[:])
src/schedule.py:157:        r.gather(5, d.h2b1[:])
src/schedule.py:158:        r.gather(7, d.rsb[:], "R p t -> S p R t")
src/schedule.py:165:    stream.batch(*d_layer.lower_loads(env, d))
src/schedule.py:176:def settle(env, *last):
src/schedule.py:223:        settle(env, d.sumsa, d.down, o.hall, o.mix, d.nat0, d.sumsb0, d.sumsb1, o.pt, o.pm, o.p, o.new, o.st, o.s, o.hp, o.t, o.inv, o.vt, o.qr, o.prod,
src/common/stream.py:24:        loads = [piece for load in loads for piece in self._cut(*load)]
src/common/stream.py:33:    def _cut(self, tensor, source, *dst):
src/common/stream.py:44:            self.batch(*loads)
src/common/env.py:10:        self.lanes, self.stream = Lanes(tc, self.nc), Stream(tc)
src/common/norms.py:8:def root(nc, s, out, bank, bias, ready, scale=1.0):
src/common/norms.py:14:def over_tiles(ap, tiles):
src/dsv2/latent.py:45:        dve.up(nc.vector.tensor_tensor(m.lat[:, :L, :], m.latg[:], norms.over_tiles(m.lrs[:], L), ALU.mult))
src/dsv2/layer.py:39:    return [(m.down, down[:640, :].rearrange("(k p) n -> p k n", p=128), m.down[:, :5, :]), (m.down, down[640:, :], m.down[:44, 5, :])]
src/dsv2/plan.py:49:    "h2b0": (A + 16544, [128, 8, 26], BF16),
src/dsv2/plan.py:50:    "h2b1": (A + 16960, [128, 8, 26], BF16),
src/dsv2/plan.py:51:    "rsa": (A + 13280, [128, 6], F32),
src/dsv2/plan.py:52:    "rsb": (A + 13312, [128, 26], F32),
src/dsv2/plan.py:54:    "rootsb": (CONST + 2592, [128, 8, 26], F32),
src/dsv2/ffn.py:9:    env.nc.gpsimd.memset(m.down[:, 5, :], 0.0)
(48 lines in all)
~~~

The grep shows warm used at src/gemma1b/attn_out.py:2,24 and src/schedule.py:31,89, all inside hunks, though output was cut at 40 of 48 lines; over_tiles and root exist in norms.py. Open: the placement of the gemma tiles at lines 70 and 71 of its plan, the lifetime of its later tiles, and the wait Tile derives from done. Does the changed kernel pass?

## Verdict

1. Memory: xga ends at A+13664, xgb at 15328, where sqa begins; rs ends at 17504, where ha begins. down0 ends at W+34560, down1 at 46848, where v0 begins. Gemma down0 and down1 end at W+62144 and 69312; cg ends at A+3264, where mean begins. xgb newly shares bytes with gemma's rootsc (A+14304 to 14816); the leave step of dsv2_attention, ahead of dsv2_out, reads rootsc.
2. Reads: leave_lower takes tile 8 alone (ffn.py:51-56), so down1 suffices. The norm root now multiplies h before its gather, behind a wait on root, so the later factors go.
3. Pieces: 4 to 9 frees partb0 at n=7 and partb1 at n=8 (ffn.py:110-112); partb1 is written again in later sections that name it. Lines 118-119 drain beside, so twelve empty steps lose nothing.
4. OPEN = 3 makes Pool wait earlier for local completion (exchange.py:16-24). Those sends are already issued, so no cycle appears.
5. Heaviest risk: separate down loads shift batches, and turns 24 and 32 share stream0. The tail's batches at turns 28 and 30 wait for left, ticked after scatter of parta, which needs d_ffn.lower and hence down0; 32 stands behind them on the same queue. That orders the increments.
6. Removing arrived and _cut alters the time of loads. The derived waits of Tile and later gemma tiles stay open, weighed as likely harmless. The likely outcome is a pass.

Forecast: passes.

## The check

~~~text
tile_stack_gemma1b_dsv2_olmo1.py: 48 modules, 2095 lines
Relative error of output 0 in the simulator: 5.162e-03
Relative error of output 1 in the simulator: 6.762e-03
Relative error of output 2 in the simulator: 7.605e-03
1 passed
~~~

## What the pass rests on

The check passed, with relative errors 5.162e-03, 6.762e-03 and 7.605e-03. The change moves the norm factor before the gather of h2a and h2b, so DVE now reads m.rs soon after its root is taken. Which waits in src/dsv2/attn_out.py order that read, and is there another wait behind which it could stand?

~~~text
$ cat -n src/dsv2/attn_out.py | sed -n '1,50p'
1	from src.common import ffn, norms
2	from src.common.consts import ALU, gain
3	from src.dsv2.config import FIRST, GEMMA_TILES as G, OWN, SPLIT, TILES
4	from src.dsv2.ffn import pack as ffn_pack
5	def run(env, m, second):
6	    nc, lanes, c, b = env.nc, env.lanes, env.c, env.banks
7	    a, z = (FIRST, OWN) if second else (0, FIRST)
8	    t = z - a
9	    parts, n = ((m.sums0, m.sums1), SPLIT) if second else ((m.sumsx,), TILES)
10	    xg, sq, out = (m.xgb, m.sqb, m.h2b) if second else (m.xga, m.sqa, m.h2a)
11	    banks, total = ((b[7], b[5]), b[6]) if second else ((b[0],), b[1])
12	    uses = [*parts, m.x1, sq, xg, m.rs, out, m.y0a, c.ident, c.ones, c.gain, c.eps, total, *banks] + [m.hall2a, m.ha] * second
13	    with lanes.section("dsv2.attn_out", uses) as s:
14	        pe, act, dve = s.pe, s.act, s.dve
15	        s.warm()
16	        fulls = [ffn.fold(nc, pe, c.ident, bank[:, : n * t], lambda r: sums[:, r, :, :]) for bank, sums in zip(banks, parts)]
17	        squared = []
18	        for i, (full, bank) in enumerate(zip(fulls, banks)):
19	            y = bank[:, : n * t].rearrange("p (n t) -> p n t", n=n)
20	            nc.vector.wait_ge(pe.sem, full)
21	            for first, last, res in ((0, G, 0), (G, TILES, G)):
22	                first, last = max(first, n * i), min(last, n * i + n)
23	                if first < last:
24	                    residual = m.y0a[:, first - res : last - res, a:z]
25	                    x1 = dve.up(nc.vector.tensor_tensor(m.x1[:, first:last, a:z], residual, y[:, first - n * i : last - n * i, :], ALU.add))
26	            tiles = slice(n * i, n * i + n)
27	            nc.scalar.wait_ge(dve.sem, x1)
28	            squared.append(act.up(norms.squares(nc, sq[:, tiles, :], m.x1[:, tiles, a:z])))
29	            nc.vector.wait_ge(dve.sem, x1)
30	            gains = norms.over_tokens(gain(c, "dsv2_g_m")[:, tiles], t)
31	            scaled = dve.up(nc.vector.tensor_tensor(xg[:, tiles, :], m.x1[:, tiles, a:z], gains, ALU.mult))
32	        for k in range(TILES):
33	            if k % n == 0:
34	                nc.tensor.wait_ge(act.sem, squared[k // n])
35	            last = nc.tensor.matmul(total[:, :t], c.ones[:, :], sq[:, k, :], start=k == 0, stop=k == TILES - 1)
36	        root = norms.root(nc, s, m.rs[:, a:z], total[:, :t], c.eps[:, 2:3], (pe, pe.up(last)))
37	        if second:
38	            s.free(dve, ffn_pack(nc, s, m), m.ha)
39	        nc.vector.wait_ge(act.sem, root)
40	        nc.vector.wait_ge(dve.sem, scaled)
41	        s.free(dve, dve.up(nc.vector.tensor_tensor(out[:], xg[:], norms.over_tiles(m.rs[:, a:z], TILES), ALU.mult)), out)
42	        s.tick(dve)
~~~

This look follows from the call norms.root in the hunk of src/dsv2/attn_out.py. Which engine writes m.rs in norms.root, and does root itself leave a wait on DVE that would order the later multiplication?

~~~text
$ cat -n src/common/norms.py | sed -n '1,25p'
1	from src.common.consts import ACT
2	def squares(nc, out, src):
3	    return nc.scalar.activation(out, src, ACT.Square)
4	def total(nc, ones, bank, sq, tiles):
5	    for k in range(tiles):
6	        last = nc.tensor.matmul(bank, ones[:, :], sq(k), start=k == 0, stop=k == tiles - 1)
7	    return last
8	def root(nc, s, out, bank, bias, ready, scale=1.0):
9	    line, count = ready
10	    nc.scalar.wait_ge(line.sem, count)
11	    log = s.act.up(nc.scalar.activation(out, bank, ACT.Ln, bias=bias, scale=scale))
12	    nc.scalar.wait_ge(s.act.sem, log)
13	    return s.act.up(nc.scalar.activation(out, out, ACT.Exp, scale=-0.5))
14	def over_tiles(ap, tiles):
15	    return ap.unsqueeze(1).to_broadcast([ap.shape[0], tiles, ap.shape[1]])
16	def over_tokens(ap, tokens):
17	    return ap.unsqueeze(2).to_broadcast([ap.shape[0], ap.shape[1], tokens])
~~~

ACT writes m.rs twice, by Ln at norms.py:11 and Exp at line 13, and root leaves no wait on DVE. Line 39 of src/dsv2/attn_out.py is the wait printed between that Exp and the DVE read at line 41; line 40 names DVE's own count. What does the check report once line 39 is gone?

The wait of DVE on act.sem at src/dsv2/attn_out.py:39 guards m.rs, which ACT writes by Ln and then Exp (src/common/norms.py:11 and 13). The change lets DVE multiply xg by m.rs at line 41, before the gather of h2a and h2b. Lines 20 and 40 wait on PE and on DVE's own count, neither of which follows the Exp. Without line 39 DVE can read m.rs while ACT has still to write it, so the race detector should name a RaceCondition between the two on m.rs in the simulator run.

~~~diff
--- a/src/dsv2/attn_out.py
+++ b/src/dsv2/attn_out.py
@@ -36,7 +36,6 @@
         root = norms.root(nc, s, m.rs[:, a:z], total[:, :t], c.eps[:, 2:3], (pe, pe.up(last)))
         if second:
             s.free(dve, ffn_pack(nc, s, m), m.ha)
-        nc.vector.wait_ge(act.sem, root)
         nc.vector.wait_ge(dve.sem, scaled)
         s.free(dve, dve.up(nc.vector.tensor_tensor(out[:], xg[:], norms.over_tiles(m.rs[:, a:z], TILES), ALU.mult)), out)
         s.tick(dve)
~~~

The build should succeed and the run should stop with a RaceCondition on the bytes of m.rs, between the ACT Ln or Exp of norms.root and the DVE multiplication at src/dsv2/attn_out.py, now line 40.

~~~text
tile_stack_gemma1b_dsv2_olmo1.py: 48 modules, 2094 lines
E   concourse.bass_interp.WorkerRaceCondition: Worker process crashed during simulation: 1 (exit code 1), 2 (exit code 1), 3 (exit code 1), 4 (exit code 1), 5 (exit code 1), 6 (exit code 1), 7 (exit code 1), 8 (exit code 1)
E   Worker 1 raised bass_rust.RaceCondition: Single-core race (core 0)
E   WRITE(timed_kernel/dsv2_rs_205) without proper synchronization with prior op READ(timed_kernel/dsv2_rs_205) which is DVE instruction #189, but this WRITE is only synchronized with DVE instructions through #187.
E   Prior Instruction I-2029 : DVE TensorTensor wait:S[lane_dve1]>=66 out=[dt.bfloat16@timed_kernel/dsv2_h2a_230_set:[[96, 128], [1, 96]]] in=[dt.float32@timed_kernel/dsv2_xga_199_set:[[96, 128], [1, 96]], dt.float32@timed_kernel/dsv2_rs_205_set:[[32, 128], [0, 16], [1, 6]]] op=AluOpType.mult  update:S[lane_dve1]++1 layer=timed_kernel
E   Current Instruction I-2027 : ACT Activation wait:S[lane_pe1]>=39 out=[dt.float32@timed_kernel/dsv2_rs_205_set:[[32, 128], [1, 6]]] in=[dt.float32@bank1_set:[[512, 128], [1, 6]], dt.float32@timed_kernel/const_eps_105_set+2:[[6, 128], [1, 1]], 1, 0] func=ActivationFunctionType.Ln  update:S[lane_act1]++1 layer=timed_kernel
E   Prior READ AP: PhysicalAccessPattern(ap=[[32, 128], [0, 16], [1, 6]], offset=0, dtype=dt.float32, dynamic_ap_info=None, memref='timed_kernel/dsv2_rs_205', memsetref='timed_kernel/dsv2_rs_205_set', shape_register=None, bass_ap=None)
E   Current WRITE AP: PhysicalAccessPattern(ap=[[32, 128], [1, 6]], offset=0, dtype=dt.float32, dynamic_ap_info=None, memref='timed_kernel/dsv2_rs_205', memsetref='timed_kernel/dsv2_rs_205_set', shape_register=None, bass_ap=None)
E   Shadow view of prior READ:1454
E   Shadow view of current WRITE:1466
E   Prior Instruction Traceback:
E     File "test_sim_stack_gemma1b_dsv2_olmo1.py", line 1161, in test_tile_stack_gemma1b_dsv2_olmo1
E       _rtest()
E     File "test_sim_stack_gemma1b_dsv2_olmo1.py", line 867, in test_tile_stack_gemma1b_dsv2_olmo1
E       _ret = tile_stack_gemma1b_dsv2_olmo1_kernel(tc, ins, outs)
E     File "src/main.py:17, in tile_stack_gemma1b_dsv2_olmo1_kernel
E       schedule__run(tc, {name: ap for name, ap in ins.items()}, outs, stack)
E     File "src/schedule.py:47, in schedule__run
E       schedule__dsv2_out(env, d, g, o)
E     File "src/schedule.py:150, in schedule__dsv2_out
E       dsv2_attn_out__run(env, d, False)
E     File "src/dsv2/attn_out.py:40, in dsv2_attn_out__run
E       s.free(dve, dve.up(nc.vector.tensor_tensor(out[:], xg[:], common_norms__over_tiles(m.rs[:, a:z], dsv2_config__TILES), common_consts__ALU.mult)), out)
E     File "src/common/order.py:23, in call
E       ins = op(*args, **kwargs)
E   Current Instruction Traceback:
E     File "test_sim_stack_gemma1b_dsv2_olmo1.py", line 1161, in test_tile_stack_gemma1b_dsv2_olmo1
E       _rtest()
E     File "test_sim_stack_gemma1b_dsv2_olmo1.py", line 867, in test_tile_stack_gemma1b_dsv2_olmo1
E       _ret = tile_stack_gemma1b_dsv2_olmo1_kernel(tc, ins, outs)
E     File "src/main.py:17, in tile_stack_gemma1b_dsv2_olmo1_kernel
E       schedule__run(tc, {name: ap for name, ap in ins.items()}, outs, stack)
E     File "src/schedule.py:47, in schedule__run
E       schedule__dsv2_out(env, d, g, o)
E     File "src/schedule.py:150, in schedule__dsv2_out
E       dsv2_attn_out__run(env, d, False)
E     File "src/dsv2/attn_out.py:36, in dsv2_attn_out__run
E       root = common_norms__root(nc, s, m.rs[:, a:z], total[:, :t], c.eps[:, 2:3], (pe, pe.up(last)))
E     File "src/common/norms.py:11, in common_norms__root
E       log = s.act.up(nc.scalar.activation(out, bank, common_consts__ACT.Ln, bias=bias, scale=scale))
E     File "src/common/order.py:23, in call
E       ins = op(*args, **kwargs)
E   caused by RuntimeError: in instruction I-2027: OpDebugInfo(OpDebugInfoData { op_name: None, tensorizer_id: None, filename: Some("tile_stack_gemma1b_dsv2_olmo1.py"), lineno: Some(88), bass_funcname: Some("common_order__Engine.__getattr__.<locals>.call"), kernel_name: Some("test_tile_stack_gemma1b_dsv2_olmo1:timed_kernel"), 
E   (The other workers' errors are in this exception's `raised`, and on stderr.)
1 failed
~~~

## Why

The change moves the norm factor ahead of the gather: in src/dsv2/attn_out.py, DVE multiplies xga or xgb by m.rs, which ACT writes by Ln and then Exp in norms.root. Line 39, the DVE wait on act.sem for root, orders that read after the Exp. With line 39 removed, the run stopped with a RaceCondition on dsv2_rs between the DVE read of the first call, which carried only a wait on lane_dve1, and the Ln write of ACT. The runs do not isolate OPEN = 3, the split down tiles, the moved loads or the missing _cut; only the passing check covers them. In these runs, where DVE multiplied by the m.rs that ACT writes, it held with a wait on ACT's count before it, and raced once that wait was removed and DVE's own count was awaited.

Read before the verdict: src/common/stream.py:1-60, src/common/exchange.py:1-75, src/dsv2/plan.py:1-75, src/schedule.py:50-129, src/schedule.py:130-209, src/common/ffn.py:1-80, src/olmo1/scores.py:1-60, src/common/ffn.py:79-140, src/gemma1b/plan.py:1-65, src/gemma1b/ffn.py:1-75.
